# Will this change to a Trainium2 kernel pass its check?

The kernel runs 3 model parts in a row (beit, qwen317, starcoder3) on the 8 cores of one Trainium2 chip. It is written with Tile and Bass and kept as a source tree under src/, which a build step joins into one file. The check builds it, runs it in the instruction-level simulator with the race detector on, and compares the outputs with a reference. The source before the change passes.

## The change

~~~diff
--- a/src/beit/config.py
+++ b/src/beit/config.py
@@ -4,4 +4,5 @@
 ORDER = (3, 4, 0, 1, 2)
 SLOT = {tile: a for a, tile in enumerate(ORDER)}
 EARLY = 2
+GROUPS = ((0, EARLY), (EARLY, TILES))
 
--- a/src/beit/load.py
+++ b/src/beit/load.py
@@ -2,7 +2,7 @@
 from src.beit.config import ORDER, SLOT, TILES
 from src.common.consts import VECS, column
 from src.common.kit import ADD, MUL
-WQKV, BV, TOEP, WO, WUP, FILL, SMALL, WDOWN, END = 2, 8, 9, 10, 12, 13, 17, 24, 25
+WQKV, BV, TOEP, WO, WUP, FILL, SMALL, WDOWN, END = 2, 8, 9, 10, 12, 13, 18, 25, 26
 X = (0, 1, 5, 6, 7)
 SEMS = ("b_pre", "b_ga")
 MIXED = (("a_in", 80),)
--- a/src/beit/mlp.py
+++ b/src/beit/mlp.py
@@ -1,48 +1,47 @@
 from src.beit import load
-from src.beit.config import FT, MT, TILES
-from src.beit.oproj import PIECE, RESIDUAL
+from src.beit.config import EARLY, FT, GROUPS, MT, TILES
+from src.beit.oproj import RESIDUAL
 from src.common import clock, exchange, stream
 from src.common.consts import column
 from src.common.kit import ACT
 SEMS = ("u_m", "u_g", "d_o", "d_ed", "d_ea", "d_sent")
 REMOTE = ("d_in0", "d_in1", "d_in2")
-LOW = 3
-PAIR = (0, 2, 4, 6, 2)
-def up_pe(k):
-    nc, s, h2T = k.nc.tensor, k.sem, k.sb("b_h2T_all")
-    clock.spin(k, 3, 10)
-    stream.landed(k, nc, load.WUP)
-    for p in range(FT // PIECE):
-        nc.wait_ge(s[f"h_in{p}"], exchange.LANDED)
-        if p == 0:
-            nc.wait_ge(s["o_d"], RESIDUAL + 2 * TILES)
-            nc.wait_ge(s["o_a"], 2 + FT // 2)
-        for m in range(MT):
-            for j in range(p * PIECE, (p + 1) * PIECE):
-                for n, (a0, a1) in enumerate(((0, LOW), (LOW, TILES))):
-                    rhs = h2T[:, :, j, a0 * 16 : a1 * 16].rearrange("p r (a q) -> p a r q", q=16)
-                    mm = nc.matmul(k.bank(2 * m + n)[:, 0 : (a1 - a0) * 128], k.sb("b_wup")[:, j, m * 128 : (m + 1) * 128], rhs, start=j == 0, stop=j == FT - 1)
-            if p == FT // PIECE - 1:
-                mm.then_inc(s["u_m"], 1)
-def up_act(k):
-    nc, s = k.nc.scalar, k.sem
+PAIR = (4, 6, 6, 6, 6)
+def up_pe(k, g, after=lambda m: None):
+    nc, s, (lo, hi) = k.nc.tensor, k.sem, GROUPS[g]
+    if g == 0:
+        clock.spin(k, 3, 10)
+        stream.landed(k, nc, load.WUP)
+    nc.wait_ge(s[f"h_in{g}"], exchange.LANDED)
     for m in range(MT):
-        nc.wait_ge(s["u_m"], m + 1)
-        for n, (a0, a1) in enumerate(((0, LOW), (LOW, TILES))):
-            nc.activation(k.sb("b_hidT")[:, m, a0 * 128 : a1 * 128], k.bank(2 * m + n)[:, 0 : (a1 - a0) * 128], ACT.Gelu_apprx_tanh,
-                          bias=column(k, "beit_b_up", m)).then_inc(s["u_g"], 1)
+        if g:
+            nc.wait_ge(s["u_g"], m + 1)
+        for j in range(FT):
+            rhs = k.sb(f"b_h2T_all{g}")[:, :, j, :].rearrange("p r (a q) -> p a r q", q=16)
+            mm = nc.matmul(k.bank(m)[:, 0 : (hi - lo) * 128], k.sb("b_wup")[:, j, m * 128 : (m + 1) * 128], rhs, start=j == 0, stop=j == FT - 1)
+        mm.then_inc(s["u_m"], 1)
+        after(m)
+def up_act(k, g, m0=0, m1=MT):
+    nc, s, (lo, hi) = k.nc.scalar, k.sem, GROUPS[g]
+    for m in range(m0, m1):
+        nc.wait_ge(s["u_m"], MT * g + m + 1)
+        nc.activation(k.sb(f"b_hidT{g}")[:, m, :], k.bank(m)[:, 0 : (hi - lo) * 128], ACT.Gelu_apprx_tanh, bias=column(k, "beit_b_up", m)).then_inc(s["u_g"], 1)
 def down_pe(k, a):
     nc, s = k.nc.tensor, k.sem
+    g = int(a >= EARLY)
+    t = a - GROUPS[g][0]
     if a == 0:
         stream.landed(k, nc, load.WDOWN)
-    if a == TILES - 1:
-        nc.wait_ge(s["d_ed"], 2)
-        nc.wait_ge(s["d_ea"], 2)
-    for n in range(2):
+        nc.wait_ge(s["o_d"], RESIDUAL + 2 * TILES)
+    for n, (beit, qwen) in enumerate((("d_ed", "x_ed"), ("d_ea", "x_ea"))):
+        if a >= EARLY:
+            nc.wait_ge(s[beit], a)
+        if a == TILES - 1:
+            nc.wait_ge(s[qwen], 2)
         for m in range(MT):
-            if a == 0 and n == 0:
-                nc.wait_ge(s["u_g"], 2 * (m + 1))
-            mm = nc.matmul(k.bank(PAIR[a] + n), k.sb("b_hidT")[:, m, a * 128 : (a + 1) * 128], k.sb("b_wdown")[:, m, n * 512 : (n + 1) * 512], start=m == 0, stop=m == MT - 1)
+            if n == 0 and t == 0:
+                nc.wait_ge(s["u_g"], MT * g + m + 1)
+            mm = nc.matmul(k.bank(PAIR[a] + n), k.sb(f"b_hidT{g}")[:, m, t * 128 : (t + 1) * 128], k.sb("b_wdown")[:, m, n * 512 : (n + 1) * 512], start=m == 0, stop=m == MT - 1)
         mm.then_inc(s["d_o"], 1)
 def down_dve(k, a):
     nc, s = k.nc.vector, k.sem
@@ -59,5 +58,5 @@
 def down_pool(k, a):
     k.nc.gpsimd.wait_ge(k.sem["d_ed"], a + 1)
     k.nc.gpsimd.wait_ge(k.sem["d_ea"], a + 1)
-    exchange.scatter(k, k.sb("b_recv")[:, a, :], k.sb("b_part")[:, a, :], "R (S q) f -> S (R q) f", f"d_in{min(a, 2)}", "d_sent")
+    exchange.scatter(k, k.sb("b_recv")[:, a, :], k.sb("b_part")[:, a, :], "R (S q) f -> S (R q) f", f"d_in{min(a, EARLY)}", "d_sent")
 
--- a/src/beit/oproj.py
+++ b/src/beit/oproj.py
@@ -1,5 +1,5 @@
 from src.beit import load
-from src.beit.config import FT, OWN, TILES
+from src.beit.config import FT, GROUPS, OWN, TILES
 from src.common import clock, exchange, stream
 from src.common.consts import column
 from src.common.counts import ROOT_LN2, STAT_LN2
@@ -9,7 +9,6 @@
 QUARTERS, QUARTER = 4, 256
 REMOTE = ("h_in0", "h_in1")
 HALF = FT // 2
-PIECE = 4
 def pe(k):
     nc, s, ident, mixo, h2 = k.nc.tensor, k.sem, k.sb("ident"), k.sb("b_mixo"), k.sb("b_h2")
     clock.spin(k, 5, 10)
@@ -67,9 +66,15 @@
     nc.wait_ge(s["flip"], ROOT_LN2 + 1)
     nc.scalar_tensor_tensor(rs[:, 1:2], mv[:, 0, 0:1], -1.0, rs[:, 0:1], MUL, MUL).then_inc(s["o_d"], 1)
     nc.tensor_scalar(k.sb("b_h2")[:, 0:512], x1[:, 0:512], mv[:, 0, 0:1], rs[:, 0:1], SUB, MUL).then_inc(s["o_d"], 1)
-    nc.wait_ge(s["o_p"], 7)
-    for j in range(HALF):
-        nc.tensor_scalar(k.sb("b_h2T")[:, j, :], k.bank_bf(4)[:, j * OWN : (j + 1) * OWN], column(k, "beit_g_m", j), column(k, "beit_b_m", j), MUL, ADD).then_inc(s["o_d"], 1)
+    nc.wait_ge(s["o_p"], 8)
+    turned = k.bank_bf(4, 2).rearrange("p (h x) -> p h x", h=2)[:, :, 0 : HALF * OWN].rearrange("p h (j t) -> p h j t", t=OWN)
+    for g, (lo, hi) in enumerate(GROUPS):
+        n = 16 * (hi - lo)
+        tmp, out = (k.sb(f"b_h2{name}{g}")[:].rearrange("p (h j) t -> p h j t", h=2) for name in ("s", "T"))
+        gain, bias = (column(k, f"beit_{name}_m", 0, FT).rearrange("p (h j) -> p h j", h=2).unsqueeze(3).to_broadcast([128, 2, HALF, n]) for name in ("g", "b"))
+        nc.tensor_tensor(tmp, turned[:, :, :, 16 * lo : 16 * hi], gain, MUL).then_inc(s["o_d"], 1)
+        nc.wait_ge(s["o_d"], 16 + 2 * g)
+        nc.tensor_tensor(out, tmp, bias, ADD).then_inc(s["o_d"], 1)
     for h in range(2):
         nc.wait_ge(s["o_p"], 9 + h)
         src = k.bank(6 + h)[:, 0 : HALF * OWN].rearrange("p (j a q) -> p a j q", j=HALF, q=16)
@@ -85,14 +90,8 @@
     nc.activation(k.sb("b_rs")[0:OWN, 0:1], k.sb("b_mv")[0:OWN, 0, 1:2], ACT.Sqrt, bias=k.sb("eps6")[0:OWN]).then_inc(s["root"], 1)
     nc.wait_ge(s["o_d"], 14)
     nc.activation(k.sb("b_h2")[:, 512:1024], k.sb("b_x1")[:, 512:1024], ACT.Identity, bias=k.sb("b_rs")[0:OWN, 1:2], scale=k.sb("b_rs")[0:OWN, 0:1]).then_inc(s["o_a"], 1)
-    nc.wait_ge(s["o_p"], 8)
-    for j in range(HALF):
-        nc.activation(k.sb("b_h2T")[:, HALF + j, :], k.bank_bf(5)[:, j * OWN : (j + 1) * OWN], ACT.Identity,
-                      bias=column(k, "beit_b_m", HALF + j), scale=column(k, "beit_g_m", HALF + j)).then_inc(s["o_a"], 1)
 def pool(k):
-    for p in range(FT // PIECE):
-        on_act = p * PIECE // HALF
-        k.nc.gpsimd.wait_ge(k.sem["o_a" if on_act else "o_d"], (p + 1) * PIECE - HALF + 2 if on_act else 15 + (p + 1) * PIECE)
-        at = slice(p * PIECE, (p + 1) * PIECE)
-        exchange.spread(k, k.sb("b_h2T_all")[:, :, at, :], k.sb("b_h2T")[:, at, :], "R p j t -> S p R j t", f"h_in{p}", "h_sent")
+    for g in range(2):
+        k.nc.gpsimd.wait_ge(k.sem["o_d"], 17 + 2 * g)
+        exchange.spread(k, k.sb(f"b_h2T_all{g}")[:], k.sb(f"b_h2T{g}")[:], "R p j t -> S p R j t", f"h_in{g}", "h_sent")
 
--- a/src/beit/plan.py
+++ b/src/beit/plan.py
@@ -13,8 +13,11 @@
                       ("b_pT", (128, 2, 640), BF), ("b_mix", (128, 5, 128), BF), ("b_gb", (128, 2, 8), BF), ("b_g32", (128, 8), F32))
     assert end <= ACTS + 30_720
     ring, _ = stack(ACTS + 30_720, ("b_h", (128, 5, 1024), BF))
-    mlp, _ = stack(ACTS, ("b_h2T_all", (128, 8, 8, 80), BF), ("b_recv", (128, 5, 1024), BF), ("b_part", (128, 5, 1024), BF),
-                   ("b_hidT", (128, 4, 640), BF), ("b_h2", (80, 1024), BF), ("b_h2T", (128, 8, 80), BF))
+    mlp, end = stack(ACTS, ("b_h2T_all0", (128, 8, 8, 32), BF), ("b_h2T_all1", (128, 8, 8, 48), BF), ("b_recv", (128, 5, 1024), BF), ("b_part", (128, 5, 1024), BF),
+                     ("b_hidT1", (128, 4, 384), BF), ("b_hidT0", (128, 4, 256), BF), ("b_h2", (80, 1024), BF), ("b_h2T0", (128, 8, 32), BF), ("b_h2T1", (128, 8, 48), BF),
+                     ("b_ylate", (128, 3, 8, 16), F32))
+    assert end <= ACTS + 40_960
+    scaled = stack(ACTS + 55_296, ("b_h2s0", (128, 8, 32), F32))[0] + stack(ACTS + 56_832, ("b_h2s1", (128, 8, 48), F32))[0]
     keep, end = stack(ACTS + 40_960, ("b_x1", (80, 1024), F32), ("b_xb", (80, 1024), F32), ("b_bo", (80, 1024), BF),
                       ("b_lsa", (80, 1024), BF), ("b_mixo", (80, 1024), BF), ("b_mixT", (128, 8, 80), BF), ("b_bv", (128, 128), BF),
                       ("b_xown", (80, 1024), BF), ("b_bn", (128, 5, 2, 6), F32), ("b_mv", (128, 5, 2), F32), ("b_rs", (128, 5), F32),
@@ -22,5 +25,5 @@
                       ("b_bdl", (128, 8), F32), ("b_lsmT", (128, 8), F32), ("b_xbT", (128, 5, 8, 16), F32), ("b_y0T", (128, 5, 128), BF),
                       ("b_ytmp", (128, 2, 8, 16), F32), ("b_ysq", (128, 2, 128), BF), ("b_y0", (128, 5, 128), BF))
     assert end <= TAIL, end - ACTS
-    return weights + weights2 + packs + folded + first + attn + ring + mlp + keep
+    return weights + weights2 + packs + folded + first + attn + ring + mlp + scaled + keep
 
--- a/src/beit/tail.py
+++ b/src/beit/tail.py
@@ -3,29 +3,32 @@
 from src.common.consts import column
 from src.common.kit import ACT, ADD, MUL
 SEMS = ("t_p", "t_d", "t_a", "t_g", "y_sent")
-SUM = (1, 2, 5, 6, 7)
 REMOTE = ("y_in0", "y_in1", "ss_in0", "ss_in1", "y0_in")
-LAND = (16, 16, 16, 32, 48)
 def reduce_pe(k, a):
     nc, s = k.nc.tensor, k.sem
-    nc.wait_ge(s[f"d_in{min(a, EARLY)}"], LAND[a] if a < EARLY else LAND[TILES - 1])
-    if a == 2:
-        nc.wait_ge(s["d_ed"], 4)
-        nc.wait_ge(s["d_ea"], 4)
-    if a == 4:
-        nc.wait_ge(s["t_a"], 4)
-    for j in range(FT):
-        mm = nc.matmul(bank(k, a)[:, j * 16 : (j + 1) * 16], k.sb("b_recv")[:, a, j * 128 : (j + 1) * 128], k.sb("pick")[:, 0:16], start=True, stop=True)
+    nc.wait_ge(s[f"d_in{a}"], exchange.LANDED)
+    nc.wait_ge(s["d_ea" if a else "d_ed"], 1)
+    rows.add_up(k, k.bank(4 + a), k.sb("b_recv")[:, a, :], FT).then_inc(s["t_p"], 1)
+def late_pe(k):
+    nc, s = k.nc.tensor, k.sem
+    nc.wait_ge(s["d_in2"], (TILES - EARLY) * exchange.LANDED)
+    nc.wait_ge(s["q_un"], 1)
+    for a in range(EARLY, TILES):
+        mm = rows.add_up(k, k.bank(0)[:, (a - EARLY) * 128 : (a - EARLY + 1) * 128], k.sb("b_recv")[:, a, :], FT)
     mm.then_inc(s["t_p"], 1)
-def bank(k, a):
-    return k.bank((0, 1, 6, 7, 5)[a])
+def late_dve(k):
+    nc, s, n = k.nc.vector, k.sem, TILES - EARLY
+    nc.wait_ge(s["t_p"], 5)
+    scale = k.sb("b_lsmT")[:].unsqueeze(1).unsqueeze(3).to_broadcast([128, n, FT, 16])
+    nc.tensor_tensor(k.sb("b_ylate")[:], k.bank(0)[:, 0 : n * 128].rearrange("p (a j q) -> p a j q", a=n, q=16), scale, MUL).then_inc(s["t_d"], 1)
+    nc.wait_ge(s["t_d"], 5)
+    out = k.sb("b_y0T")[:, EARLY:TILES, :].rearrange("p a (j q) -> p a j q", q=16)
+    nc.tensor_tensor(out, k.sb("b_ylate")[:], k.sb("b_xbT")[:, EARLY:TILES, :, :], ADD).then_inc(s["t_d"], 1)
 def reduce_dve(k, a):
-    nc, s, tmp = k.nc.vector, k.sem, k.sb("b_ytmp")[:, a % 2, :, :]
-    nc.wait_ge(s["t_p"], SUM[a])
-    if a >= 2:
-        nc.wait_ge(s["t_d"], 2 * a - 2)
+    nc, s, tmp = k.nc.vector, k.sem, k.sb("b_ytmp")[:, a, :, :]
+    nc.wait_ge(s["t_p"], a + 1)
     scale = k.sb("b_lsmT")[:].unsqueeze(2).to_broadcast([128, FT, 16])
-    nc.tensor_tensor(tmp, bank(k, a)[:, 0:128].rearrange("p (j q) -> p j q", q=16), scale, MUL).then_inc(s["t_d"], 1)
+    nc.tensor_tensor(tmp, k.bank(4 + a)[:, 0:128].rearrange("p (j q) -> p j q", q=16), scale, MUL).then_inc(s["t_d"], 1)
     nc.wait_ge(s["t_d"], 2 * a + 1)
     nc.tensor_tensor(k.sb("b_y0T")[:, a, :], tmp.rearrange("p j q -> p (j q)"), k.sb("b_xbT")[:, a, :, :].rearrange("p j q -> p (j q)"), ADD).then_inc(s["t_d"], 1)
 def square_act(k, a):
@@ -35,7 +38,6 @@
 def square_pe(k, a):
     nc, s = k.nc.tensor, k.sem
     nc.wait_ge(s["t_a"], a + 1)
-    nc.wait_ge(s["d_ea" if a else "d_ed"], 3)
     for j in range(FT):
         mm = nc.matmul(k.bank(4 + a)[0:16, 0:1], k.sb("b_ysq")[:, a, j * 16 : (j + 1) * 16], k.sb("ones")[:, 0:1], start=j == 0, stop=j == FT - 1)
     mm.then_inc(s["t_p"], 1)
@@ -52,21 +54,21 @@
     op.then_inc(s["t_g"], 1)
 def early_pool(k, a):
     k.nc.gpsimd.wait_ge(k.sem["t_g"], a + 1)
-    exchange.spread(k, k.sb("q_h_all")[:, a, :, :], k.sb("b_hg")[:, a, :], "R p t -> S p R t", f"y_in{a}", "y_sent")
+    exchange.spread(k, k.sb(f"q_h_all{a}")[:], k.sb("b_hg")[:, a, :], "R p t -> S p R t", f"y_in{a}", "y_sent")
 def square_pool(k, a):
     k.nc.gpsimd.wait_ge(k.sem["t_a"], a + 3)
     exchange.spread(k, k.sb("q_ss_all")[:, a : a + 1], k.sb("q_ss")[:, a : a + 1], "R q c -> S (R q) c", f"ss_in{a}", "y_sent")
 def rows_pe(k, a):
     nc, s = k.nc.tensor, k.sem
-    nc.wait_ge(s["t_d"], 2 * a + 2)
+    nc.wait_ge(s["t_d"], 2 * a + 2 if a < EARLY else 6)
     nc.wait_ge(s["q_un"], 2)
     if a >= 2:
         nc.wait_ge(s["t_a"], a + 3)
-    nc.transpose(k.bank_bf(a % 2)[:, 0:128], k.sb("b_y0T")[:, a, :], k.sb("ident")[:]).then_inc(s["t_p"], 1)
+    nc.transpose(k.bank_bf(1 + a % 2)[:, 0:128], k.sb("b_y0T")[:, a, :], k.sb("ident")[:]).then_inc(s["t_p"], 1)
 def rows_act(k, a):
     nc, s = k.nc.scalar, k.sem
-    nc.wait_ge(s["t_p"], a + 8)
-    nc.activation(k.sb("b_y0")[:, a, :], k.bank_bf(a % 2)[:, 0:128], ACT.Copy).then_inc(s["t_a"], 1)
+    nc.wait_ge(s["t_p"], a + 6)
+    nc.activation(k.sb("b_y0")[:, a, :], k.bank_bf(1 + a % 2)[:, 0:128], ACT.Copy).then_inc(s["t_a"], 1)
 def rows_pool(k):
     def place(a):
         tile = k.y0_all[ORDER[a] * 128 : ORDER[a] * 128 + 128, :]
--- a/src/common/mlp.py
+++ b/src/common/mlp.py
@@ -10,9 +10,11 @@
     nc.wait_ge(s[f"{M.arrived}{a}"], exchange.LANDED)
     if M.half and a:
         nc.wait_ge(s["p_sent"], M.sent)
+    if not M.half and not a:
+        nc.wait_ge(s["d_sent"], 5 * exchange.SENT)
     for g in range(M.tiles // 4):
         out = k.sb(f"{M.input}{a}")[:, 4 * g : 4 * g + 4, :].rearrange("p j (r q) -> p r j q", q=16)
-        src = k.sb(M.gathered)[:, a, :, 64 * g : 64 * g + 64].rearrange("p r (j q) -> p r j q", q=16)
+        src = k.sb(f"{M.gathered}{a}")[:, :, 64 * g : 64 * g + 64].rearrange("p r (j q) -> p r j q", q=16)
         nc.tensor_copy(out, src).then_inc(s["m_o"], 1)
 def ordered(k, M, a, j):
     if j % 4 == 0:
--- a/src/qwen/attn.py
+++ b/src/qwen/attn.py
@@ -14,7 +14,7 @@
 def scores_pe(k, a):
     nc, s, qkT = k.nc.tensor, k.sem, k.sb("q_qkT")
     nc.wait_ge(s["q_td"], 2 * a + 1)
-    nc.wait_ge(*((s["q_ex"], 2) if a else (s["d_ea"], 5)))
+    nc.wait_ge(*((s["q_ex"], 2) if a else (s["u_g"], 8)))
     for g in range(2):
         ps = k.bank(3)[:, g * 256 : g * 256 + 128 * (a + 1)]
         if a:
--- a/src/qwen/load.py
+++ b/src/qwen/load.py
@@ -2,22 +2,22 @@
 from src.common.kit import MUL
 WQ = FILL
 WKV = WQ + 1
-WO = BEIT_END + 3
+WO = BEIT_END + 2
 WDOWN = WO + 3
 END = WDOWN + 6
-GATE_UP = (WKV + 2, BEIT_END, BEIT_END + 1, BEIT_END + 2, WO + 1, WO + 2)
+GATE_UP = (WKV + 2, WKV + 3, BEIT_END, BEIT_END + 1, WO + 1, WO + 2)
 SEMS = ("q_small_in", "q_gain")
 def gate_up(k, c, n, credits):
     return k.sb("q_wgu")[:, c, :, n * 256 : (n + 1) * 256], rows(k, f"qwen317_w_{('gate', 'up')[n]}")[:, :, c * 256 : (c + 1) * 256], credits
 def first_loads(k):
     out = [(k.sb("q_wqkv")[:, :, lo : lo + n], rows(k, f"qwen317_w_{name}"), None) for name, lo, n in (("q", 0, 256), ("k", 256, 128), ("v", 384, 128))]
-    out.append(gate_up(k, 0, 0, None))
+    out += [gate_up(k, 0, 0, None), gate_up(k, 0, 1, None)]
     assert len(out) == SMALL - FILL
     return out
 def loads(k):
     normed, handed, joined = (("h_in1", 16),), (("y_in1", 16), ("ss_in1", 16)), (("h2_in0", 16),)
-    out = [gate_up(k, 0, 1, MIXED), gate_up(k, 1, 0, MIXED), gate_up(k, 1, 1, normed), (k.sb("q_wo")[:], rows(k, "qwen317_w_o"), normed),
-           gate_up(k, 2, 0, normed), gate_up(k, 2, 1, handed)]
+    out = [gate_up(k, 1, 0, MIXED), gate_up(k, 1, 1, MIXED), (k.sb("q_wo")[:], rows(k, "qwen317_w_o"), normed),
+           gate_up(k, 2, 0, handed), gate_up(k, 2, 1, handed)]
     down = rows(k, "qwen317_w_down")
     out += [(k.sb("q_wdown")[:, m, :], down[:, m, :], handed if m < 3 else joined) for m in range(6)]
     assert len(out) == END - BEIT_END
--- a/src/qwen/oproj.py
+++ b/src/qwen/oproj.py
@@ -17,22 +17,24 @@
     for c in range(c0, c1):
         if a == 0 and c < 2:
             nc.wait_ge(s["q_pe"], 1)
+        if c >= 2:
+            nc.wait_ge(s["d_ea" if c == 3 else "d_ed"], 4 + a)
         for g in range(2):
             mm = nc.matmul(k.bank(4 + c), k.sb("q_mixT")[:, a, g, :], k.sb("q_wo")[:, g, c * 512 : (c + 1) * 512], start=g == 0, stop=g == 1)
         mm.then_inc(s["x_o"], 1)
 def empty_dve(k, a):
     for c in (0, 2):
         k.nc.vector.wait_ge(k.sem["x_o"], 4 * a + c + 1)
-        k.nc.vector.tensor_copy(k.sb("q_part")[:, a, c * 512 : (c + 1) * 512], k.bank(4 + c)).then_inc(k.sem["x_ed"], 1)
+        k.nc.vector.tensor_copy(k.sb("q_opart")[:, a, c * 512 : (c + 1) * 512], k.bank(4 + c)).then_inc(k.sem["x_ed"], 1)
 def empty_act(k, a):
     for c in (1, 3):
         k.nc.scalar.wait_ge(k.sem["x_o"], 4 * a + c + 1)
-        k.nc.scalar.activation(k.sb("q_part")[:, a, c * 512 : (c + 1) * 512], k.bank(4 + c), ACT.Copy).then_inc(k.sem["x_ea"], 1)
+        k.nc.scalar.activation(k.sb("q_opart")[:, a, c * 512 : (c + 1) * 512], k.bank(4 + c), ACT.Copy).then_inc(k.sem["x_ea"], 1)
 def empty_pool(k, a):
     nc, s = k.nc.gpsimd, k.sem
     nc.wait_ge(s["x_ed"], 2 * a + 2)
     nc.wait_ge(s["x_ea"], 2 * a + 2)
-    exchange.scatter(k, k.sb("q_recv_o")[:, a, :], k.sb("q_part")[:, a, :], "R (S q) c -> S (R q) c", f"o_in{a}", "p_sent")
+    exchange.scatter(k, k.sb("q_recv_o")[:, a, :], k.sb("q_opart")[:, a, :], "R (S q) c -> S (R q) c", f"o_in{a}", "p_sent")
 def sum_pe(k, a):
     nc, s = k.nc.tensor, k.sem
     nc.wait_ge(s[f"o_in{a}"], exchange.LANDED)
@@ -69,5 +71,5 @@
     nc.tensor_tensor(rows.tiles(k.sb("q_h2T")[:, a, :]), rows.tiles(k.sb("r_g")[:, a, 0:256]), rows.each_tile(rs, FT), MUL).then_inc(s["x_d"], 1)
 def norm_pool(k, a):
     k.nc.gpsimd.wait_ge(k.sem["x_d"], 3 * a + 3)
-    exchange.spread(k, k.sb("q_h2_all")[:, a, :, :], k.sb("q_h2T")[:, a, :], "R p c -> S p R c", f"h2_in{a}", "sent")
+    exchange.spread(k, k.sb(f"q_h2_all{a}")[:], k.sb("q_h2T")[:, a, :], "R p c -> S p R c", f"h2_in{a}", "sent")
 
--- a/src/qwen/plan.py
+++ b/src/qwen/plan.py
@@ -6,25 +6,23 @@
     weights, end = stack(W2, ("q_wqkv", (128, 16, 512), BF), ("q_wo", (128, 2, 2048), BF), ("q_wgu", (128, 3, 16, 512), BF), ("q_wdown", (128, 6, 2048), BF))
     assert end == ACTS
     early, end = stack(TAIL, ("q_ss", (16, 2), F32), ("q_ss_all", (128, 2), F32), ("q_cs", (128, 2, 2, 64), BF), ("q_gn", (128, 2, 128), BF))
-    attn, end = stack(ACTS + 20_480, ("q_un", (128, 2, 512), F32), ("q_rope", (128, 4, 3, 64), F32), ("q_qk", (128, 2, 3, 128), BF), ("q_qkT", (128, 2, 3, 128), BF))
-    assert end == ACTS + 30_720
-    attn2, end = stack(ACTS + 34_816, ("q_junk", (128, 3, 128), BF), ("q_v", (128, 2, 128), BF), ("q_p", (128, 2, 2, 256), BF), ("q_pT", (128, 2, 4, 128), BF),
-                       ("q_small", (128, 64), F32))
-    assert end <= ACTS + 40_960
+    attn, end = stack(W1, ("q_hT0", (128, 16, 128), BF), ("q_hT1", (128, 16, 128), BF), ("q_un", (128, 2, 512), F32), ("q_rope", (128, 4, 3, 64), F32),
+                      ("q_qk", (128, 2, 3, 128), BF), ("q_qkT", (128, 2, 3, 128), BF), ("q_junk", (128, 3, 128), BF), ("q_v", (128, 2, 128), BF), ("q_p", (128, 2, 2, 256), BF),
+                      ("q_pT", (128, 2, 4, 128), BF), ("q_small", (128, 64), F32))
+    assert end <= W1 + 27_136
+    attn2, _ = stack(W1, ("q_opart", (128, 2, 2048), BF))
     attn3, end = stack(ACTS + 45_568, ("b_hg", (128, 2, 256), BF), ("q_mixT", (128, 2, 2, 128), BF))
     attn4, end = stack(ACTS + 49_152, ("q_tab", (128, 2, 4, 3, 64), F32))
     gains, _ = stack(ACTS + 56_064, ("q_gnrow", (1, 256), BF))
-    recv, end = stack(W1 + 35_328, ("q_recv_o", (128, 2, 2048), BF))
-    assert end == W2
+    wide = [row for name in ("q_h_all", "q_h2_all") for row in stack(ACTS, (f"{name}0", (128, 8, 256), BF))[0] + stack(ACTS + 33_792, (f"{name}1", (128, 8, 256), BF))[0]]
+    recv, _ = stack(ACTS + 4_096, ("q_recv_o", (128, 2, 2048), BF))
     recv2, _ = stack(W2, ("q_recv", (128, 2, 2048), BF))
-    wide, _ = stack(ACTS, ("q_h_all", (128, 2, 8, 256), BF), ("q_h2_all", (128, 2, 8, 256), BF))
-    turned = stack(ACTS + 8_192, ("q_hT0", (128, 16, 128), BF))[0] + stack(ACTS + 30_720, ("q_hT1", (128, 16, 128), BF))[0]
-    inputs, _ = stack(ACTS + 28_672, ("q_hx0", (128, 16, 128), BF), ("q_hx1", (128, 16, 128), BF))
+    inputs = stack(ACTS + 20_480, ("q_hx0", (128, 16, 128), BF))[0] + stack(ACTS + 26_624, ("q_hx1", (128, 16, 128), BF))[0]
     tok, _ = stack(TAIL + 64, ("m_tok", (128, 2, 256), BF))
-    part, _ = stack(ACTS, ("q_part", (128, 2, 2048), BF))
+    part, _ = stack(ACTS + 12_288, ("q_part", (128, 2, 2048), BF))
     acts, end = stack(ACTS + 40_960, ("q_x1T", (128, 2, 256), F32), ("q_h2T", (128, 2, 256), BF), ("q_y1T", (128, 2, 384), BF), ("q_y1", (128, 2, 256), BF),
                       *mlp.ROWS, ("r_sq", (128, 2, 256), F32), ("r_g", (128, 2, 384), F32), ("r_tok", (128, 2, 64), F32), ("r_rs", (128, 2, 16), F32),
                       ("s_mom", (128, 2, 48), F32), ("s_h", (128, 2, 384), BF))
     assert end <= ACTS + 58_880, end - ACTS
-    return weights + early + attn + attn2 + attn3 + attn4 + gains + recv + recv2 + wide + turned + inputs + tok + part + acts
+    return weights + early + attn + attn2 + attn3 + attn4 + gains + recv + recv2 + wide + inputs + tok + part + acts
 
--- a/src/qwen/qkv.py
+++ b/src/qwen/qkv.py
@@ -8,11 +8,9 @@
 def order_dve(k, a):
     nc = k.nc.vector
     nc.wait_ge(k.sem[f"y_in{a}"], exchange.LANDED)
-    if a:
-        nc.wait_ge(k.sem["d_o"], 10)
     for g in range(4):
         out = k.sb(f"q_hT{a}")[:, 4 * g : 4 * g + 4, :].rearrange("p j (r q) -> p r j q", q=16)
-        src = k.sb("q_h_all")[:, a, :, 64 * g : 64 * g + 64].rearrange("p r (j q) -> p r j q", q=16)
+        src = k.sb(f"q_h_all{a}")[:, :, 64 * g : 64 * g + 64].rearrange("p r (j q) -> p r j q", q=16)
         nc.tensor_copy(out, src).then_inc(k.sem["q_gd"], 1)
 def pe(k, a, j0, j1):
     nc, s = k.nc.tensor, k.sem
@@ -27,7 +25,6 @@
         mm.then_inc(s["q_qkv"], 1)
 def root_act(k, a):
     nc, s, small = k.nc.scalar, k.sem, k.sb("q_small")
-    nc.wait_ge(s["h_sent"], 2 * exchange.SENT)
     nc.wait_ge(s[f"ss_in{a}"], exchange.LANDED)
     nc.activation(small[:, RS + a : RS + a + 1], k.sb("q_ss_all")[:, a : a + 1], ACT.Sqrt, bias=k.sb("eps6")[:], scale=1.0 / 1024).then_inc(s["root"], 1)
 def root_dve(k, a):
@@ -38,7 +35,6 @@
     nc, s, small = k.nc.scalar, k.sem, k.sb("q_small")
     nc.wait_ge(s["flip"], ROOT_QIN + a + 1)
     nc.wait_ge(s["q_qkv"], a + 1)
-    nc.wait_ge(s["d_sent"], 5 * exchange.SENT)
     nc.activation(k.sb("q_un")[:, a, :], k.bank(a), ACT.Copy, scale=small[:, RS + a : RS + a + 1]).then_inc(s["q_un"], 1)
     nc.wait_ge(s["q_un"], a + 1)
     for h in range(3):
--- a/src/sections/first.py
+++ b/src/sections/first.py
@@ -21,33 +21,34 @@
     consts.pe(k, 2)
     q_load.gains_pe(k)
     b_oproj.pe(k)
-    b_mlp.up_pe(k)
-    for a in range(5):
-        b_mlp.down_pe(k, a)
-        if a in (2, 3):
-            b_tail.reduce_pe(k, a - 2)
-        if a in (3, 4):
-            b_tail.square_pe(k, a - 3)
+    b_mlp.up_pe(k, 0)
+    b_mlp.down_pe(k, 0)
+    b_mlp.down_pe(k, 1)
+    b_mlp.up_pe(k, 1, lambda m: m % 2 and b_tail.reduce_pe(k, m // 2))
+    b_tail.square_pe(k, 0)
+    b_tail.square_pe(k, 1)
+    b_mlp.down_pe(k, 2)
     q_qkv.pe(k, 0, 0, 16)
-    for a in (2, 3, 4):
-        b_tail.reduce_pe(k, a)
     q_qkv.pe(k, 1, 0, 8)
     q_attn.turn_pe(k, 0)
     q_qkv.pe(k, 1, 8, 12)
     q_attn.scores_pe(k, 0)
     q_qkv.pe(k, 1, 12, 16)
+    b_mlp.down_pe(k, 3)
     q_attn.weights_pe(k, 0)
     q_attn.mix_pe(k, 0)
     q_oproj.pe(k, 0, 0, 2)
     q_attn.turn_pe(k, 1)
     q_oproj.pe(k, 0, 2, 4)
     q_attn.scores_pe(k, 1)
+    b_mlp.down_pe(k, 4)
     q_attn.weights_pe(k, 1)
     q_attn.mix_pe(k, 1)
     q_oproj.sum_pe(k, 0)
     q_oproj.pe(k, 1, 0, 2)
     q_oproj.square_pe(k, 0)
     q_oproj.pe(k, 1, 2, 4)
+    b_tail.late_pe(k)
     for a in range(5):
         b_tail.rows_pe(k, a)
 def act(k):
@@ -56,21 +57,26 @@
     b_ln1.act(k)
     b_attn.act(k)
     b_oproj.act(k)
-    b_mlp.up_act(k)
-    for a in range(5):
-        b_mlp.down_act(k, a)
-        if a in (2, 3):
-            b_tail.square_act(k, a - 2)
-        if a in (3, 4):
-            b_tail.square_out(k, a - 3)
+    b_mlp.up_act(k, 0)
+    b_mlp.down_act(k, 0)
+    b_mlp.down_act(k, 1)
+    b_mlp.up_act(k, 1, 0, 2)
+    b_tail.square_act(k, 0)
+    b_mlp.up_act(k, 1, 2, 4)
+    b_tail.square_act(k, 1)
+    b_tail.square_out(k, 0)
+    b_tail.square_out(k, 1)
     k.warm("Sqrt", 5)
+    b_mlp.down_act(k, 2)
     q_qkv.root_act(k, 0)
     q_qkv.root_act(k, 1)
     q_qkv.empty_act(k, 0)
     q_attn.soft_act(k, 0)
+    b_mlp.down_act(k, 3)
     q_qkv.empty_act(k, 1)
     q_oproj.empty_act(k, 0)
     q_attn.soft_act(k, 1)
+    b_mlp.down_act(k, 4)
     k.warm("Sqrt", 2)
     q_oproj.rows_act(k, 0)
     q_oproj.empty_act(k, 1)
@@ -87,11 +93,12 @@
     b_load.small_dve(k)
     q_load.gains_dve(k)
     b_oproj.dve(k)
-    for a in range(5):
-        b_mlp.down_dve(k, a)
-        if a in (2, 3):
-            b_tail.reduce_dve(k, a - 2)
-            b_tail.gain_dve(k, a - 2)
+    b_mlp.down_dve(k, 0)
+    b_mlp.down_dve(k, 1)
+    for a in (0, 1):
+        b_tail.reduce_dve(k, a)
+        b_tail.gain_dve(k, a)
+    b_mlp.down_dve(k, 2)
     q_qkv.order_dve(k, 0)
     q_qkv.order_dve(k, 1)
     q_qkv.root_dve(k, 0)
@@ -99,21 +106,22 @@
     q_qkv.rotate_dve(k, 0)
     q_attn.turn_dve(k, 0)
     q_attn.soft_dve(k, 0)
-    for a in (2, 3, 4):
-        b_tail.reduce_dve(k, a)
     q_attn.norm_dve(k, 0)
     q_attn.weights_dve(k, 0)
     q_attn.mix_dve(k, 0)
+    b_mlp.down_dve(k, 3)
     q_qkv.rotate_dve(k, 1)
     q_oproj.empty_dve(k, 0)
     q_attn.turn_dve(k, 1)
     q_attn.soft_dve(k, 1)
+    b_mlp.down_dve(k, 4)
     q_attn.norm_dve(k, 1)
     q_attn.weights_dve(k, 1)
     q_attn.mix_dve(k, 1)
     q_oproj.rows_dve(k, 0)
     q_oproj.norm_dve(k, 0)
     q_oproj.empty_dve(k, 1)
+    b_tail.late_dve(k)
 def pool(k):
     consts.pool(k)
     b_fold.scale_pool(k)
@@ -121,15 +129,18 @@
     b_oproj.residual_pool(k)
     b_oproj.pool(k)
     q_load.tables_pool(k)
-    for a in range(5):
-        b_mlp.down_pool(k, a)
-        if a in (2, 3):
-            b_tail.early_pool(k, a - 2)
-        if a in (3, 4):
-            b_tail.square_pool(k, a - 3)
+    b_mlp.down_pool(k, 0)
+    b_mlp.down_pool(k, 1)
+    b_tail.early_pool(k, 0)
+    b_tail.early_pool(k, 1)
+    b_tail.square_pool(k, 0)
+    b_tail.square_pool(k, 1)
+    b_mlp.down_pool(k, 2)
     q_qkv.value_pool(k, 0)
     q_qkv.value_pool(k, 1)
+    b_mlp.down_pool(k, 3)
     q_oproj.empty_pool(k, 0)
+    b_mlp.down_pool(k, 4)
     q_oproj.norm_pool(k, 0)
     q_oproj.empty_pool(k, 1)
 def sp(k):
--- a/src/star/load.py
+++ b/src/star/load.py
@@ -2,18 +2,15 @@
 from src.common.mlp import CHUNK, CHUNKS
 from src.qwen.load import END as QWEN_END
 WUP = QWEN_END
-LATE = WUP + CHUNKS
-BUP = LATE + 1
+BUP = WUP + CHUNKS
 BDOWN = BUP + 1
 WDOWN = BDOWN + 1
 END = WDOWN + 2 * CHUNKS
-LAST = 23
 def loads(k):
     out, up = [], rows(k, "starcoder3_w_up")
     for c in range(CHUNKS):
         at = slice(c * CHUNK, (c + 1) * CHUNK)
-        out.append((k.sb("s_wup")[:, 0:LAST, at], up[:, 0:LAST, at], (("u_m", 4), ("h2_in0", 16))))
-    out.append((k.sb("s_wup")[:, LAST, :], up[:, LAST, :], (("x_p", 3),)))
+        out.append((k.sb("s_wup")[:, :, at], up[:, :, at], (("x_o", 8), ("p_sent", 32), ("h2_in1", 16))))
     out.append((k.sb("s_bup")[0:1, :], k.ins["starcoder3_b_up"][:].unsqueeze(0), (("m_o", 8),)))
     bias = k.ins["starcoder3_b_down"][:].rearrange("(j c) -> j c", j=8)
     out.append((k.sb("s_bd")[:], bias.unsqueeze(1).to_broadcast([8, 16, 384]), None))
--- a/src/star/mlp.py
+++ b/src/star/mlp.py
@@ -15,7 +15,6 @@
     nc, s, a, c, n = k.nc.tensor, k.sem, u // CHUNKS, u % CHUNKS, M.unit + u
     if a == 0:
         stream.landed(k, nc, load.WUP + c)
-        stream.landed(k, nc, load.LATE)
     if u == 0:
         stream.landed(k, nc, load.BUP)
     nc.wait_ge(s["m_h"], n - 1)
--- a/src/star/norm.py
+++ b/src/star/norm.py
@@ -88,5 +88,5 @@
     nc.tensor_tensor(rows.tiles(h), rows.tiles(g), rows.each_token(column(k, "starcoder3_b_m", 0, FT), FT), ADD).then_inc(s["f_d"], 1)
 def norm_pool(k, a):
     k.nc.gpsimd.wait_ge(k.sem["f_d"], 9 * a + 9)
-    exchange.spread(k, k.sb("s_h_all")[:, a, :, :], k.sb("s_h")[:, a, :], "R p c -> S p R c", f"h3_in{a}", "sent")
+    exchange.spread(k, k.sb(f"s_h_all{a}")[:], k.sb("s_h")[:, a, :], "R p c -> S p R c", f"h3_in{a}", "sent")
 
--- a/src/star/plan.py
+++ b/src/star/plan.py
@@ -10,8 +10,9 @@
     down, _ = stack(W2 + 24_576, ("s_wdown", (128, 6, 3072), BF))
     outs, end = stack(W2 + 73_728, ("y2_sb0", (128, 8, 384), BF), ("y2_sb1", (128, 8, 384), BF))
     assert end <= ACTS
-    wide, end = stack(ACTS + 16_384, ("s_h_all", (128, 2, 8, 384), BF), ("s_part", (128, 2, 3072), BF))
-    assert end == ACTS + 40_960
-    inputs = stack(ACTS + 8_192, ("s_hx0", (128, 24, 128), BF), ("s_bup", (1, 768), BF))[0] + stack(ACTS, ("s_hx1", (128, 24, 128), BF))[0]
-    return up + recv + down + outs + wide + inputs
+    part, end = stack(W2 + 61_440, ("s_part", (128, 2, 3072), BF))
+    assert end == W2 + 73_728
+    wide, _ = stack(ACTS + 20_480, ("s_h_all0", (128, 8, 384), BF), ("s_h_all1", (128, 8, 384), BF))
+    inputs = stack(ACTS, ("s_hx0", (128, 24, 128), BF), ("s_bup", (1, 768), BF))[0] + stack(ACTS + 12_288, ("s_hx1", (128, 24, 128), BF))[0]
+    return up + recv + down + outs + part + wide + inputs
 
~~~

## Review

The change moves many tiles, so the first question is where the memory regions W1, W2, ACTS and TAIL lie, and which files place tiles with stack.

~~~text
$ grep -rnE 'stack\(|ACTS =|TAIL =|W1 =|W2 =|W1,|TAIL,' src
src/qwen/plan.py:4:from src.common.layout import ACTS, TAIL, W1, W2
src/qwen/plan.py:6:    weights, end = stack(W2, ("q_wqkv", (128, 16, 512), BF), ("q_wo", (128, 2, 2048), BF), ("q_wgu", (128, 3, 16, 512), BF), ("q_wdown", (128, 6, 2048), BF))
src/qwen/plan.py:8:    early, end = stack(TAIL, ("q_ss", (16, 2), F32), ("q_ss_all", (128, 2), F32), ("q_cs", (128, 2, 2, 64), BF), ("q_gn", (128, 2, 128), BF))
src/qwen/plan.py:9:    attn, end = stack(ACTS + 20_480, ("q_un", (128, 2, 512), F32), ("q_rope", (128, 4, 3, 64), F32), ("q_qk", (128, 2, 3, 128), BF), ("q_qkT", (128, 2, 3, 128), BF))
src/qwen/plan.py:11:    attn2, end = stack(ACTS + 34_816, ("q_junk", (128, 3, 128), BF), ("q_v", (128, 2, 128), BF), ("q_p", (128, 2, 2, 256), BF), ("q_pT", (128, 2, 4, 128), BF),
src/qwen/plan.py:14:    attn3, end = stack(ACTS + 45_568, ("b_hg", (128, 2, 256), BF), ("q_mixT", (128, 2, 2, 128), BF))
src/qwen/plan.py:15:    attn4, end = stack(ACTS + 49_152, ("q_tab", (128, 2, 4, 3, 64), F32))
src/qwen/plan.py:16:    gains, _ = stack(ACTS + 56_064, ("q_gnrow", (1, 256), BF))
src/qwen/plan.py:17:    recv, end = stack(W1 + 35_328, ("q_recv_o", (128, 2, 2048), BF))
src/qwen/plan.py:19:    recv2, _ = stack(W2, ("q_recv", (128, 2, 2048), BF))
src/qwen/plan.py:20:    wide, _ = stack(ACTS, ("q_h_all", (128, 2, 8, 256), BF), ("q_h2_all", (128, 2, 8, 256), BF))
src/qwen/plan.py:21:    turned = stack(ACTS + 8_192, ("q_hT0", (128, 16, 128), BF))[0] + stack(ACTS + 30_720, ("q_hT1", (128, 16, 128), BF))[0]
src/qwen/plan.py:22:    inputs, _ = stack(ACTS + 28_672, ("q_hx0", (128, 16, 128), BF), ("q_hx1", (128, 16, 128), BF))
src/qwen/plan.py:23:    tok, _ = stack(TAIL + 64, ("m_tok", (128, 2, 256), BF))
src/qwen/plan.py:24:    part, _ = stack(ACTS, ("q_part", (128, 2, 2048), BF))
src/qwen/plan.py:25:    acts, end = stack(ACTS + 40_960, ("q_x1T", (128, 2, 256), F32), ("q_h2T", (128, 2, 256), BF), ("q_y1T", (128, 2, 384), BF), ("q_y1", (128, 2, 256), BF),
src/main.py:43:        rows, end = arena.stack(CONSTS, *consts.rows())
src/main.py:44:        assert end <= W1, end
src/common/arena.py:17:def stack(offset, *rows):
src/common/layout.py:2:W1 = 3_328
src/common/layout.py:3:W2 = W1 + 43_520
src/common/layout.py:4:ACTS = W2 + 98_304
src/common/layout.py:5:TAIL = ACTS + 66_176
src/beit/plan.py:3:from src.common.layout import ACTS, TAIL, W1
src/beit/plan.py:5:    weights, _ = stack(W1, ("b_toep", (128, 2, 1152), BF), ("b_wqkv", (128, 3, 8, 128), BF), ("b_wo", (128, 8, 1024), BF),
src/beit/plan.py:7:    folded, _ = stack(W1 + 35_328, ("b_wf", (128, 3, 8, 128), BF), ("b_bvb", (128, 128), F32), ("b_vrow", (1, 128), F32), ("b_one", (1, 128), F32),
src/beit/plan.py:9:    weights2, _ = stack(ACTS + 40_960, ("b_p", (128, 3, 640), BF))
src/beit/plan.py:10:    packs, _ = stack(ACTS + 55_296, ("vec_rows0", (128, 128), BF), ("vec_rows1", (128, 128), BF), ("vec_rows2", (128, 128), BF))
src/beit/plan.py:11:    first, _ = stack(ACTS, ("b_x", (128, 5, 1024), BF), ("b_hT", (128, 8, 640), BF))
src/beit/plan.py:12:    attn, end = stack(ACTS + 20_480, ("b_qT", (128, 2, 640), BF), ("b_kT", (128, 640), BF), ("b_v", (128, 5, 128), BF),
src/beit/plan.py:15:    ring, _ = stack(ACTS + 30_720, ("b_h", (128, 5, 1024), BF))
src/beit/plan.py:16:    mlp, _ = stack(ACTS, ("b_h2T_all", (128, 8, 8, 80), BF), ("b_recv", (128, 5, 1024), BF), ("b_part", (128, 5, 1024), BF),
src/beit/plan.py:18:    keep, end = stack(ACTS + 40_960, ("b_x1", (80, 1024), F32), ("b_xb", (80, 1024), F32), ("b_bo", (80, 1024), BF),
src/beit/plan.py:24:    assert end <= TAIL, end - ACTS
src/star/plan.py:3:from src.common.layout import ACTS, W1, W2
src/star/plan.py:5:    up, end = stack(W1, ("s_wup", (128, 24, 768), BF), ("s_bd", (128, 384), BF), ("s_res", (128, 2, 384), F32),
src/star/plan.py:8:    recv, end = stack(W2 + 8_192, ("s_recv", (128, 2, 3072), BF), ("s_y2", (128, 2, 384), BF), ("s_t", (128, 2, 256), F32))
src/star/plan.py:10:    down, _ = stack(W2 + 24_576, ("s_wdown", (128, 6, 3072), BF))
src/star/plan.py:11:    outs, end = stack(W2 + 73_728, ("y2_sb0", (128, 8, 384), BF), ("y2_sb1", (128, 8, 384), BF))
src/star/plan.py:13:    wide, end = stack(ACTS + 16_384, ("s_h_all", (128, 2, 8, 384), BF), ("s_part", (128, 2, 3072), BF))
(41 lines in all)
~~~

The grep showed the regions: W1 = 3,328, W2 = W1+43,520, ACTS = W2+98,304, TAIL = ACTS+66,176, with stacks in the beit, qwen and star plans. Which widths do the tiles of src/beit/plan.py have, and what lies in W1, where the change puts the qwen attention tiles and q_opart?

~~~text
$ cat -n src/beit/plan.py | sed -n '1,26p'
1	from src.common.arena import stack
2	from src.common.kit import BF, F32
3	from src.common.layout import ACTS, TAIL, W1
4	def plan():
5	    weights, _ = stack(W1, ("b_toep", (128, 2, 1152), BF), ("b_wqkv", (128, 3, 8, 128), BF), ("b_wo", (128, 8, 1024), BF),
6	                       ("b_wup", (128, 8, 512), BF), ("b_wdown", (128, 4, 1024), BF))
7	    folded, _ = stack(W1 + 35_328, ("b_wf", (128, 3, 8, 128), BF), ("b_bvb", (128, 128), F32), ("b_vrow", (1, 128), F32), ("b_one", (1, 128), F32),
8	                      ("b_kb", (128, 1), F32))
9	    weights2, _ = stack(ACTS + 40_960, ("b_p", (128, 3, 640), BF))
10	    packs, _ = stack(ACTS + 55_296, ("vec_rows0", (128, 128), BF), ("vec_rows1", (128, 128), BF), ("vec_rows2", (128, 128), BF))
11	    first, _ = stack(ACTS, ("b_x", (128, 5, 1024), BF), ("b_hT", (128, 8, 640), BF))
12	    attn, end = stack(ACTS + 20_480, ("b_qT", (128, 2, 640), BF), ("b_kT", (128, 640), BF), ("b_v", (128, 5, 128), BF),
13	                      ("b_pT", (128, 2, 640), BF), ("b_mix", (128, 5, 128), BF), ("b_gb", (128, 2, 8), BF), ("b_g32", (128, 8), F32))
14	    assert end <= ACTS + 30_720
15	    ring, _ = stack(ACTS + 30_720, ("b_h", (128, 5, 1024), BF))
16	    mlp, _ = stack(ACTS, ("b_h2T_all", (128, 8, 8, 80), BF), ("b_recv", (128, 5, 1024), BF), ("b_part", (128, 5, 1024), BF),
17	                   ("b_hidT", (128, 4, 640), BF), ("b_h2", (80, 1024), BF), ("b_h2T", (128, 8, 80), BF))
18	    keep, end = stack(ACTS + 40_960, ("b_x1", (80, 1024), F32), ("b_xb", (80, 1024), F32), ("b_bo", (80, 1024), BF),
19	                      ("b_lsa", (80, 1024), BF), ("b_mixo", (80, 1024), BF), ("b_mixT", (128, 8, 80), BF), ("b_bv", (128, 128), BF),
20	                      ("b_xown", (80, 1024), BF), ("b_bn", (128, 5, 2, 6), F32), ("b_mv", (128, 5, 2), F32), ("b_rs", (128, 5), F32),
21	                      ("b_nmax", (128, 10), F32), ("b_sum", (128, 10), F32), ("b_rec", (128, 10), F32), ("b_q8", (128, 1), F32),
22	                      ("b_bdl", (128, 8), F32), ("b_lsmT", (128, 8), F32), ("b_xbT", (128, 5, 8, 16), F32), ("b_y0T", (128, 5, 128), BF),
23	                      ("b_ytmp", (128, 2, 8, 16), F32), ("b_ysq", (128, 2, 128), BF), ("b_y0", (128, 5, 128), BF))
24	    assert end <= TAIL, end - ACTS
25	    return weights + weights2 + packs + folded + first + attn + ring + mlp + keep
~~~

The page gave widths: b_wdown lies at W1+35,328 to W1+43,520, and b_h2s0 falls on b_mixT and b_h2s1 on b_xown. Open hazards: the scratch over these tiles, the o_d count behind RESIDUAL, bank reuse, p_sent, s_wup over W1. How does src/beit/oproj.py count and read?

~~~text
$ cat -n src/beit/oproj.py | sed -n '1,80p'
1	from src.beit import load
2	from src.beit.config import FT, OWN, TILES
3	from src.common import clock, exchange, stream
4	from src.common.consts import column
5	from src.common.counts import ROOT_LN2, STAT_LN2
6	from src.common.kit import ACT, ADD, MUL, SUB
7	SEMS = ("o_p", "o_d", "o_a", "o_xb", "h_sent")
8	RESIDUAL = 19
9	QUARTERS, QUARTER = 4, 256
10	REMOTE = ("h_in0", "h_in1")
11	HALF = FT // 2
12	PIECE = 4
13	def pe(k):
14	    nc, s, ident, mixo, h2 = k.nc.tensor, k.sem, k.sb("ident"), k.sb("b_mixo"), k.sb("b_h2")
15	    clock.spin(k, 5, 10)
16	    nc.wait_ge(s["a_in"], exchange.LANDED * TILES)
17	    turn(nc, (k.bank_bf(0), k.bank_bf(1)), mixo, ident, s["o_p"])
18	    nc.wait_ge(s["o_d"], 1)
19	    nc.wait_ge(s["o_a"], 1)
20	    for n in range(QUARTERS):
21	        for j in range(FT):
22	            if n == 0 and j % HALF == 0:
23	                stream.landed(k, nc, load.WO + j // HALF)
24	            mm = nc.matmul(quarter(k, n), k.sb("b_mixT")[:, j, :], k.sb("b_wo")[:, j, n * QUARTER : (n + 1) * QUARTER], start=j == 0, stop=j == FT - 1)
25	        mm.then_inc(s["o_p"], 1)
26	    turn(nc, (k.bank_bf(4), k.bank_bf(5)), h2, ident, s["o_p"], ((s["o_d"], 15), (s["o_a"], 2)))
27	    nc.wait_ge(s["o_d"], 12)
28	    for j in range(FT):
29	        t = nc.transpose(k.bank(6 + j // HALF)[:, j % HALF * OWN : (j % HALF + 1) * OWN], k.sb("b_x1")[:, j * 128 : (j + 1) * 128], k.sb("ident32")[0:OWN, 0:OWN])
30	        if j % HALF == HALF - 1:
31	            t.then_inc(s["o_p"], 1)
32	def quarter(k, n):
33	    return k.bank(n)[0:OWN, 0:QUARTER]
34	def residual_pool(k):
35	    nc, s, xb = k.nc.gpsimd, k.sem["o_xb"], k.sb("b_xb")
36	    nc.wait_ge(k.sem["l_ve"], TILES)
37	    for n in range(7):
38	        stream.landed(k, nc, load.SMALL + n)
39	    nc.tensor_tensor(xb[:], k.sb("b_bo")[:], k.sb("b_lsa")[:], MUL).then_inc(s, 1)
40	    nc.wait_ge(s, 1)
41	    nc.tensor_tensor(xb[:], xb[:], k.sb("b_xown")[:], ADD).then_inc(s, 1)
42	def turn(nc, banks, src, ident, done, ready=None):
43	    for j in range(FT):
44	        if ready and j % HALF == 0:
45	            nc.wait_ge(*ready[j // HALF])
46	        t = nc.transpose(banks[j // HALF][:, j % HALF * OWN : (j % HALF + 1) * OWN], src[:, j * 128 : (j + 1) * 128], ident[0:OWN, 0:OWN])
47	        if j % HALF == HALF - 1:
48	            t.then_inc(done, 1)
49	def dve(k):
50	    nc, s, x1, xb = k.nc.vector, k.sem, k.sb("b_x1"), k.sb("b_xb")
51	    bn, mv, rs = k.sb("b_bn")[0:OWN], k.sb("b_mv")[0:OWN], k.sb("b_rs")[0:OWN]
52	    nc.wait_ge(s["o_p"], 1)
53	    nc.tensor_copy(k.sb("b_mixT")[:, 0:HALF, :], k.bank_bf(0)[:, 0 : HALF * OWN].rearrange("p (j t) -> p j t", t=OWN)).then_inc(s["o_d"], 1)
54	    nc.wait_ge(s["o_xb"], 2)
55	    for n in range(QUARTERS):
56	        at = slice(n * QUARTER, (n + 1) * QUARTER)
57	        nc.wait_ge(s["o_p"], 3 + n)
58	        nc.tensor_tensor(x1[:, at], quarter(k, n), k.sb("b_lsa")[:, at], MUL).then_inc(s["o_d"], 1)
59	        nc.wait_ge(s["o_d"], 3 * n + 2)
60	        nc.tensor_tensor(x1[:, at], x1[:, at], xb[:, at], ADD).then_inc(s["o_d"], 1)
61	        nc.wait_ge(s["o_d"], 3 * n + 3)
62	        nc.bn_stats(out=bn[:, n // 2, n % 2, :], in_=x1[:, at]).then_inc(s["o_d"], 1)
63	    nc.wait_ge(s["o_d"], 13)
64	    nc.bn_aggr(out=mv[:, 0, :], in_=bn[:, 0:2, :, :].rearrange("p a b c -> p (a b) c")).then_inc(s["stat"], 1)
65	    nc.wait_ge(s["root"], ROOT_LN2 + 1)
66	    nc.reciprocal(rs[:, 0:1], rs[:, 0:1]).then_inc(s["flip"], 1)
67	    nc.wait_ge(s["flip"], ROOT_LN2 + 1)
68	    nc.scalar_tensor_tensor(rs[:, 1:2], mv[:, 0, 0:1], -1.0, rs[:, 0:1], MUL, MUL).then_inc(s["o_d"], 1)
69	    nc.tensor_scalar(k.sb("b_h2")[:, 0:512], x1[:, 0:512], mv[:, 0, 0:1], rs[:, 0:1], SUB, MUL).then_inc(s["o_d"], 1)
70	    nc.wait_ge(s["o_p"], 7)
71	    for j in range(HALF):
72	        nc.tensor_scalar(k.sb("b_h2T")[:, j, :], k.bank_bf(4)[:, j * OWN : (j + 1) * OWN], column(k, "beit_g_m", j), column(k, "beit_b_m", j), MUL, ADD).then_inc(s["o_d"], 1)
73	    for h in range(2):
74	        nc.wait_ge(s["o_p"], 9 + h)
75	        src = k.bank(6 + h)[:, 0 : HALF * OWN].rearrange("p (j a q) -> p a j q", j=HALF, q=16)
76	        out = k.sb("b_xbT")[:, :, h * HALF : (h + 1) * HALF, :]
77	        for a in range(TILES):
78	            bias = k.sb("b_bdl")[:, h * HALF : (h + 1) * HALF].unsqueeze(2).to_broadcast([128, HALF, 16])
79	            nc.tensor_tensor(out[:, a, :, :], src[:, a, :, :], bias, ADD).then_inc(s["o_d"], 1)
80	def act(k):
~~~

In the shared MLP the change adds a wait on d_sent under not M.half and not a, and makes q_part and q_opart separate tiles. What does src/common/mlp.py wait for before it writes inputs and partial sums?

~~~text
$ cat -n src/common/mlp.py | sed -n '1,80p'
1	from src.common import exchange, stream
2	from src.common.kit import ACT, BF
3	CHUNKS, CHUNK = 3, 256
4	SEMS = ("m_o", "m_u", "m_s", "m_h", "m_t", "m_e", "m_d", "m_ed", "m_ea", "p_sent")
5	REMOTE = ("p_in0", "p_in1", "p_in2", "p_in3", "p_last")
6	ROWS = [("m_hid", (128, 2, 6, 128), BF), ("m_silu", (128, 2, CHUNK), BF)]
7	FIRST_BANK = 2
8	def order_dve(k, M, a):
9	    nc, s = k.nc.vector, k.sem
10	    nc.wait_ge(s[f"{M.arrived}{a}"], exchange.LANDED)
11	    if M.half and a:
12	        nc.wait_ge(s["p_sent"], M.sent)
13	    for g in range(M.tiles // 4):
14	        out = k.sb(f"{M.input}{a}")[:, 4 * g : 4 * g + 4, :].rearrange("p j (r q) -> p r j q", q=16)
15	        src = k.sb(M.gathered)[:, a, :, 64 * g : 64 * g + 64].rearrange("p r (j q) -> p r j q", q=16)
16	        nc.tensor_copy(out, src).then_inc(s["m_o"], 1)
17	def ordered(k, M, a, j):
18	    if j % 4 == 0:
19	        k.nc.tensor.wait_ge(k.sem["m_o"], M.order + M.tiles // 4 * a + j // 4 + 1)
20	def turn_pe(k, M, u):
21	    nc, s, n, a = k.nc.tensor, k.sem, M.unit + u, u // CHUNKS
22	    nc.wait_ge(s["m_h"], n + 1)
23	    nc.wait_ge(s["m_e"], n)
24	    if u % CHUNKS == 0:
25	        nc.wait_ge(s["m_ed"], (M.first + M.chunks * a) // 2)
26	    for m in range(2):
27	        t = nc.transpose(k.bank_bf(4)[:, m * 128 : (m + 1) * 128], k.sb("m_tok")[:, n % 2, m * 128 : (m + 1) * 128], k.sb("ident")[:])
28	    t.then_inc(s["m_t"], 1)
29	def turn_dve(k, M, u):
30	    nc, s, n, a, c = k.nc.vector, k.sem, M.unit + u, u // CHUNKS, u % CHUNKS
31	    nc.wait_ge(s["m_t"], n + 1)
32	    if c == 0 and M.half:
33	        nc.wait_ge(s["m_d"], M.before * (a + 1))
34	    nc.tensor_copy(k.sb("m_hid")[:, a, 2 * c : 2 * c + 2, :], k.bank_bf(4)[:, 0:CHUNK].rearrange("p (m t) -> p m t", m=2)).then_inc(s["m_e"], 1)
35	def down_pe(k, M, a, last_turn):
36	    nc, s = k.nc.tensor, k.sem
37	    for c in range(M.chunks):
38	        n = M.first + M.chunks * a + c
39	        if c >= 4:
40	            nc.wait_ge(s["m_ea" if c % 2 else "m_ed"], (n - 4) // 2 + 1)
41	        elif c == 0 and n:
42	            nc.wait_ge(s["m_ed"], n // 2)
43	            nc.wait_ge(s["m_ea"], n // 2)
44	        for m in range(6):
45	            if c == 0 and a == 0:
46	                stream.landed(k, nc, M.down_load + m)
47	            if c == 0 and m == 0:
48	                nc.wait_ge(s["m_e"], M.unit + CHUNKS * a + 2)
49	            if c == 0 and m == 4:
50	                last_turn()
51	                nc.wait_ge(s["m_e"], M.unit + CHUNKS * (a + 1))
52	            bank = FIRST_BANK if c == 0 else 4 + c % 4
53	            mm = nc.matmul(k.bank(bank), k.sb("m_hid")[:, a, m, :], k.sb(M.down)[:, m, c * 512 : (c + 1) * 512], start=m == 0, stop=m == 5)
54	        mm.then_inc(s["m_d"], 1)
55	def down_dve(k, M, a):
56	    empty(k, k.nc.vector, M, a, 0)
57	def down_act(k, M, a):
58	    empty(k, k.nc.scalar, M, a, 1)
59	def empty(k, engine, M, a, odd):
60	    s = k.sem
61	    if M.sent:
62	        engine.wait_ge(s["p_sent"], M.sent)
63	    for c in range(odd, M.chunks, 2):
64	        engine.wait_ge(s["m_d"], M.first + M.chunks * a + c + 1)
65	        out, ps = k.sb(M.part)[:, a, c * 512 : (c + 1) * 512], k.bank(4 + c % 4 if c else FIRST_BANK)
66	        if odd:
67	            engine.activation(out, ps, ACT.Copy).then_inc(s["m_ea"], 1)
68	        else:
69	            engine.tensor_copy(out, ps).then_inc(s["m_ed"], 1)
70	def down_pool_in_two(k, M, a):
71	    nc, s, n, half = k.nc.gpsimd, k.sem, M.first + M.chunks * a, M.chunks // 2
72	    for lo, hi, landed in ((0, half, f"p_in{M.half + a}"), (half, M.chunks, "p_last")):
73	        nc.wait_ge(s["m_ed"], n // 2 + (hi + 1) // 2)
74	        nc.wait_ge(s["m_ea"], n // 2 + hi // 2)
75	        at = slice(lo * 512, hi * 512)
76	        exchange.scatter(k, k.sb(M.recv)[:, a, at], k.sb(M.part)[:, a, at], "R (S q) c -> S (R q) c", landed, "p_sent")
77	def down_pool(k, M, a):
78	    nc, s, n = k.nc.gpsimd, k.sem, M.first + M.chunks * (a + 1)
79	    nc.wait_ge(s["m_ed"], n // 2)
80	    nc.wait_ge(s["m_ea"], n // 2)
~~~

RESIDUAL is 19 and o_d reaches 19 before the ten residual adds in either version, so that count holds; M.half selects the new d_sent wait. Who uses p_sent, d_sent, u_m, u_g and o_a, and what are SENT and LANDED?

~~~text
$ grep -rnE 'p_sent|d_sent|"u_m"|"u_g"|"o_a"|SENT =|LANDED =|def bank|def add_up|sent=|half=|h_sent|Mlp\(|namedtuple|gathered' src
src/qwen/mlp.py:7:    arrived, gathered, input, tiles, order = "h2_in", "q_h2_all", "q_hx", FT, 0
src/qwen/qkv.py:30:    nc.wait_ge(s["h_sent"], 2 * exchange.SENT)
src/qwen/qkv.py:41:    nc.wait_ge(s["d_sent"], 5 * exchange.SENT)
src/qwen/oproj.py:35:    exchange.scatter(k, k.sb("q_recv_o")[:, a, :], k.sb("q_part")[:, a, :], "R (S q) c -> S (R q) c", f"o_in{a}", "p_sent")
src/sections/fourth.py:5:SENDS = {"a_sent": 5, "h_sent": 2, "d_sent": 5, "y_sent": 4, "p_sent": 7, "sent": 4}
src/sections/fourth.py:13:    exchange.first_waits(k, sp, {"y2_in1": 1}, sent=9)
src/common/kit.py:17:    def bank(self, b, n=1):
src/common/kit.py:19:    def bank_bf(self, b, n=1):
src/common/mlp.py:4:SEMS = ("m_o", "m_u", "m_s", "m_h", "m_t", "m_e", "m_d", "m_ed", "m_ea", "p_sent")
src/common/mlp.py:12:        nc.wait_ge(s["p_sent"], M.sent)
src/common/mlp.py:15:        src = k.sb(M.gathered)[:, a, :, 64 * g : 64 * g + 64].rearrange("p r (j q) -> p r j q", q=16)
src/common/mlp.py:62:        engine.wait_ge(s["p_sent"], M.sent)
src/common/mlp.py:76:        exchange.scatter(k, k.sb(M.recv)[:, a, at], k.sb(M.part)[:, a, at], "R (S q) c -> S (R q) c", landed, "p_sent")
src/common/mlp.py:81:    exchange.scatter(k, k.sb(M.recv)[:, a, :], k.sb(M.part)[:, a, :], "R (S q) c -> S (R q) c", f"p_in{M.half + a}", "p_sent")
src/common/rows.py:1:def add_up(k, ps, recv, tiles):
src/common/exchange.py:3:LANDED, SENT = 16, 16
src/common/exchange.py:18:def first_waits(k, engine, landed, sent=0):
src/beit/tail.py:20:def bank(k, a):
src/beit/mlp.py:7:SEMS = ("u_m", "u_g", "d_o", "d_ed", "d_ea", "d_sent")
src/beit/mlp.py:19:            nc.wait_ge(s["o_a"], 2 + FT // 2)
src/beit/mlp.py:26:                mm.then_inc(s["u_m"], 1)
src/beit/mlp.py:30:        nc.wait_ge(s["u_m"], m + 1)
src/beit/mlp.py:33:                          bias=column(k, "beit_b_up", m)).then_inc(s["u_g"], 1)
src/beit/mlp.py:44:                nc.wait_ge(s["u_g"], 2 * (m + 1))
src/beit/mlp.py:62:    exchange.scatter(k, k.sb("b_recv")[:, a, :], k.sb("b_part")[:, a, :], "R (S q) f -> S (R q) f", f"d_in{min(a, 2)}", "d_sent")
src/beit/attn.py:42:def banks(k, u):
src/beit/oproj.py:7:SEMS = ("o_p", "o_d", "o_a", "o_xb", "h_sent")
src/beit/oproj.py:19:    nc.wait_ge(s["o_a"], 1)
src/beit/oproj.py:26:    turn(nc, (k.bank_bf(4), k.bank_bf(5)), h2, ident, s["o_p"], ((s["o_d"], 15), (s["o_a"], 2)))
src/beit/oproj.py:83:    nc.activation(k.sb("b_mixT")[:, HALF:FT, :], k.bank_bf(1)[:, 0 : HALF * OWN].rearrange("p (j t) -> p j t", t=OWN), ACT.Copy).then_inc(s["o_a"], 1)
src/beit/oproj.py:87:    nc.activation(k.sb("b_h2")[:, 512:1024], k.sb("b_x1")[:, 512:1024], ACT.Identity, bias=k.sb("b_rs")[0:OWN, 1:2], scale=k.sb("b_rs")[0:OWN, 0:1]).then_inc(s["o_a"], 1)
src/beit/oproj.py:91:                      bias=column(k, "beit_b_m", HALF + j), scale=column(k, "beit_g_m", HALF + j)).then_inc(s["o_a"], 1)
src/beit/oproj.py:95:        k.nc.gpsimd.wait_ge(k.sem["o_a" if on_act else "o_d"], (p + 1) * PIECE - HALF + 2 if on_act else 15 + (p + 1) * PIECE)
src/beit/oproj.py:97:        exchange.spread(k, k.sb("b_h2T_all")[:, :, at, :], k.sb("b_h2T")[:, at, :], "R p j t -> S p R j t", f"h_in{p}", "h_sent")
src/star/mlp.py:10:    arrived, gathered, input, tiles, order = "h3_in", "s_h_all", "s_hx", FT, 8
src/star/load.py:15:        out.append((k.sb("s_wup")[:, 0:LAST, at], up[:, 0:LAST, at], (("u_m", 4), ("h2_in0", 16))))
~~~

The load indices SMALL and END of src/beit/load.py shift under the change, and LATE is removed. Which lines map a load index to a queue, semaphore or credit?

~~~text
$ grep -rnE . src/common/stream.py
1:from src.common.sems import RING
2:RUN = 512
3:def names():
4:    return [f"ring{n}" for n in range(RING)]
5:def issue(k, loads, first, first_short=1 << 30):
6:    sp = k.nc.sync
7:    for n, (out, src, credit) in enumerate(loads, first):
8:        if n >= RING:
9:            sp.wait_ge(k.sem[f"ring{n % RING}"], 16 * (n // RING))
10:        long = n >= first_short and len(src.shape) == 2 and src.shape[1] > RUN
11:        for name, count in credit or ():
12:            sp.wait_ge(k.sem[name], count)
13:        sp.dma_start(out=out, in_=src, max_dma_last_dim=RUN if long else None).then_inc(k.sem[f"ring{n % RING}"], 16)
14:def landed(k, engine, n):
15:    engine.wait_ge(k.sem[f"ring{n % RING}"], 16 * (n // RING + 1))
~~~

Banks 0 to 3 pass from up_pe to q_qkv.pe and the attention, and the wait on d_o in order_dve is dropped. How do the steps of src/qwen/attn.py use the banks and which counts do they wait for?

~~~text
$ cat -n src/qwen/attn.py | sed -n '1,80p'
1	from src.common.kit import ACT, ADD, FREE, MAX, MUL
2	from src.qwen.config import DH, SCALE
3	from src.qwen.qkv import FR, FS
4	SEMS = ("q_tab", "q_t", "q_td", "q_s", "q_sd", "q_ex", "q_nd", "q_pt", "q_pe", "q_mm", "q_me")
5	MX, SUM = 20, 28
6	def turn_pe(k, a):
7	    nc, s = k.nc.tensor, k.sem
8	    nc.wait_ge(s["q_rot"], 7 * a + 7)
9	    if a:
10	        nc.wait_ge(s["q_td"], 1)
11	    for h in range(3):
12	        t = nc.transpose(k.bank_bf(2)[:, h * 128 : (h + 1) * 128], k.sb("q_qk")[:, a, h, :], k.sb("ident")[:])
13	    t.then_inc(s["q_t"], 1)
14	def scores_pe(k, a):
15	    nc, s, qkT = k.nc.tensor, k.sem, k.sb("q_qkT")
16	    nc.wait_ge(s["q_td"], 2 * a + 1)
17	    nc.wait_ge(*((s["q_ex"], 2) if a else (s["d_ea"], 5)))
18	    for g in range(2):
19	        ps = k.bank(3)[:, g * 256 : g * 256 + 128 * (a + 1)]
20	        if a:
21	            nc.matmul(ps[:, 0:128], qkT[:, a, g, :], qkT[:, 0, 2, :], start=True, stop=True)
22	        diag = ps[:, a * 128 : (a + 1) * 128]
23	        nc.matmul(diag, k.sb("ident")[:], k.sb("mask")[:], start=True, stop=False)
24	        mm = nc.matmul(diag, qkT[:, a, g, :], qkT[:, a, 2, :], start=False, stop=True)
25	    mm.then_inc(s["q_s"], 1)
26	def weights_pe(k, a):
27	    nc, s = k.nc.tensor, k.sem
28	    nc.wait_ge(s["q_nd"], 3 * a + 3)
29	    if a:
30	        nc.wait_ge(s["x_ed"], 1)
31	    for g in range(2):
32	        for c in range(a + 1):
33	            at = (g * (a + 1) + c) * 128
34	            t = nc.transpose(k.bank_bf(4)[:, at : at + 128], k.sb("q_p")[:, a, g, c * 128 : (c + 1) * 128], k.sb("ident")[:])
35	    t.then_inc(s["q_pt"], 1)
36	def mix_pe(k, a):
37	    nc, s = k.nc.tensor, k.sem
38	    nc.wait_ge(s["q_pe"], a + 1)
39	    nc.wait_ge(s["q_v"], a + 1)
40	    if a:
41	        nc.wait_ge(s["x_ea"], 1)
42	    for g in range(2):
43	        for c in range(a + 1):
44	            mm = nc.matmul(k.bank(5)[:, g * 128 : (g + 1) * 128], k.sb("q_v")[:, c, :], k.sb("q_pT")[:, a, g * (a + 1) + c, :], start=c == 0, stop=c == a)
45	    mm.then_inc(s["q_mm"], 1)
46	def turn_dve(k, a):
47	    nc, s = k.nc.vector, k.sem
48	    nc.wait_ge(s["q_t"], a + 1)
49	    nc.tensor_copy(k.sb("q_qkT")[:, a, :, :], k.bank_bf(2)[:, 0:384].rearrange("p (h t) -> p h t", h=3)).then_inc(s["q_td"], 1)
50	    small = k.sb("q_small")
51	    nc.tensor_scalar(small[:, FS + 2 * a : FS + 2 * a + 2], small[:, FR + 4 * a : FR + 4 * a + 2], SCALE, 0.0, MUL, ADD).then_inc(s["q_td"], 1)
52	def soft_dve(k, a):
53	    nc, s, small = k.nc.vector, k.sem, k.sb("q_small")
54	    mx = small[:, MX + 2 * a : MX + 2 * a + 2]
55	    nc.wait_ge(s["q_s"], a + 1)
56	    nc.tensor_reduce(mx, k.bank(3)[:, 0:512].rearrange("p (g r) -> p g r", g=2)[:, :, 0 : 128 * (a + 1)], axis=FREE, op=MAX, negate=True).then_inc(s["q_sd"], 1)
57	    nc.wait_ge(s["q_sd"], 2 * a + 1)
58	    nc.wait_ge(s["q_td"], 2 * a + 2)
59	    nc.tensor_tensor(mx, mx, small[:, FS + 2 * a : FS + 2 * a + 2], MUL).then_inc(s["q_sd"], 1)
60	def soft_act(k, a):
61	    nc, s, small = k.nc.scalar, k.sem, k.sb("q_small")
62	    nc.wait_ge(s["q_sd"], 2 * a + 2)
63	    for g in range(2):
64	        n = 2 * a + g
65	        nc.activation(k.sb("q_p")[:, a, g, 0 : 128 * (a + 1)], k.bank(3)[:, g * 256 : g * 256 + 128 * (a + 1)], ACT.Exp, bias=small[:, MX + n : MX + n + 1],
66	                      scale=small[:, FS + n : FS + n + 1], accum_out=small[:, SUM + n : SUM + n + 1]).then_inc(s["q_ex"], 1)
67	def norm_dve(k, a):
68	    nc, s, small = k.nc.vector, k.sem, k.sb("q_small")
69	    tot = small[:, SUM + 2 * a : SUM + 2 * a + 2]
70	    nc.wait_ge(s["q_ex"], 2 * a + 2)
71	    nc.reciprocal(tot, tot).then_inc(s["q_nd"], 1)
72	    nc.wait_ge(s["q_nd"], 3 * a + 1)
73	    for g in range(2):
74	        p = k.sb("q_p")[:, a, g, 0 : 128 * (a + 1)]
75	        nc.tensor_scalar(p, p, tot[:, g : g + 1], 0.0, MUL, ADD).then_inc(s["q_nd"], 1)
76	def weights_dve(k, a):
77	    nc, s, n = k.nc.vector, k.sem, 2 * (a + 1)
78	    nc.wait_ge(s["q_pt"], a + 1)
79	    nc.tensor_copy(k.sb("q_pT")[:, a, 0:n, :], k.bank_bf(4)[:, 0 : n * 128].rearrange("p (n t) -> p n t", n=n)).then_inc(s["q_pe"], 1)
80	def mix_dve(k, a):
~~~

Bank reuse also concerns the output projection and late_pe in bank 0: which banks do src/qwen/oproj.py's sum_pe, square_pe and pe write, and who has read them before?

~~~text
$ cat -n src/qwen/oproj.py | sed -n '1,75p'
1	from src.common import exchange, rows, stream
2	from src.common.consts import column
3	from src.common.counts import ROOT_QMLP, STAT_QMLP
4	from src.common.kit import ACT, ADD, FREE, MUL
5	from src.qwen import load
6	from src.qwen.config import D, FT
7	SEMS = ("x_o", "x_ed", "x_ea", "x_p", "x_d", "x_sq")
8	REMOTE = ("o_in0", "o_in1", "h2_in0", "h2_in1")
9	def pe(k, a, c0=0, c1=4):
10	    nc, s = k.nc.tensor, k.sem
11	    if a == 0 and c0 == 0:
12	        stream.landed(k, nc, load.WO)
13	    nc.wait_ge(s["q_me"], a + 1)
14	    if a:
15	        nc.wait_ge(s["x_ed"], 2)
16	        nc.wait_ge(s["x_ea"], 2)
17	    for c in range(c0, c1):
18	        if a == 0 and c < 2:
19	            nc.wait_ge(s["q_pe"], 1)
20	        for g in range(2):
21	            mm = nc.matmul(k.bank(4 + c), k.sb("q_mixT")[:, a, g, :], k.sb("q_wo")[:, g, c * 512 : (c + 1) * 512], start=g == 0, stop=g == 1)
22	        mm.then_inc(s["x_o"], 1)
23	def empty_dve(k, a):
24	    for c in (0, 2):
25	        k.nc.vector.wait_ge(k.sem["x_o"], 4 * a + c + 1)
26	        k.nc.vector.tensor_copy(k.sb("q_part")[:, a, c * 512 : (c + 1) * 512], k.bank(4 + c)).then_inc(k.sem["x_ed"], 1)
27	def empty_act(k, a):
28	    for c in (1, 3):
29	        k.nc.scalar.wait_ge(k.sem["x_o"], 4 * a + c + 1)
30	        k.nc.scalar.activation(k.sb("q_part")[:, a, c * 512 : (c + 1) * 512], k.bank(4 + c), ACT.Copy).then_inc(k.sem["x_ea"], 1)
31	def empty_pool(k, a):
32	    nc, s = k.nc.gpsimd, k.sem
33	    nc.wait_ge(s["x_ed"], 2 * a + 2)
34	    nc.wait_ge(s["x_ea"], 2 * a + 2)
35	    exchange.scatter(k, k.sb("q_recv_o")[:, a, :], k.sb("q_part")[:, a, :], "R (S q) c -> S (R q) c", f"o_in{a}", "p_sent")
36	def sum_pe(k, a):
37	    nc, s = k.nc.tensor, k.sem
38	    nc.wait_ge(s[f"o_in{a}"], exchange.LANDED)
39	    if a == 0:
40	        nc.wait_ge(s["q_ex"], 4)
41	    else:
42	        nc.wait_ge(s["root"], ROOT_QMLP + 1)
43	    rows.add_up(k, k.bank(3), k.sb("q_recv_o")[:, a, :], FT).then_inc(s["x_p"], 1)
44	def square_pe(k, a):
45	    nc, s = k.nc.tensor, k.sem
46	    nc.wait_ge(s["stat"], STAT_QMLP + a + 1)
47	    nc.matmul(k.bank(3)[:, 256:272], k.sb("ones32")[:].to_broadcast([128, 128]), k.sb("r_tok")[:, a, 0:16], start=True, stop=True).then_inc(s["x_p"], 1)
48	def rows_dve(k, a):
49	    nc, s, x1 = k.nc.vector, k.sem, k.sb("q_x1T")[:, a, :]
50	    nc.wait_ge(s["x_p"], 2 * a + 1)
51	    y0 = k.sb("b_y0T")[:, a, :].unsqueeze(1).to_broadcast([128, 2, 128])
52	    nc.tensor_tensor(x1.rearrange("p (n c) -> p n c", n=2), k.bank(3)[:, 0:256].rearrange("p (n c) -> p n c", n=2), y0, ADD).then_inc(s["x_d"], 1)
53	    nc.wait_ge(s["x_d"], 3 * a + 1)
54	    gain = rows.each_token(column(k, "qwen317_g_m", 0, FT), FT)
55	    nc.tensor_tensor(rows.tiles(k.sb("r_g")[:, a, 0:256]), rows.tiles(x1), gain, MUL).then_inc(s["x_d"], 1)
56	    nc.wait_ge(s["x_sq"], a + 1)
57	    nc.tensor_reduce(k.sb("r_tok")[:, a, 0:16], rows.by_token(k.sb("r_sq")[:, a, :]), axis=FREE, op=ADD).then_inc(s["stat"], 1)
58	def rows_act(k, a):
59	    nc, s = k.nc.scalar, k.sem
60	    nc.wait_ge(s["x_d"], 3 * a + 1)
61	    nc.activation(k.sb("r_sq")[:, a, :], k.sb("q_x1T")[:, a, :], ACT.Square).then_inc(s["x_sq"], 1)
62	    nc.wait_ge(s["x_p"], 2 * a + 2)
63	    nc.activation(k.sb("r_rs")[:, a, :], k.bank(3)[:, 256:272], ACT.Sqrt, bias=k.sb("eps6")[:], scale=1.0 / D).then_inc(s["root"], 1)
64	def norm_dve(k, a):
65	    nc, s, rs = k.nc.vector, k.sem, k.sb("r_rs")[:, a, :]
66	    nc.wait_ge(s["root"], ROOT_QMLP + a + 1)
67	    nc.reciprocal(rs, rs).then_inc(s["flip"], 1)
68	    nc.wait_ge(s["flip"], ROOT_QMLP + a + 1)
69	    nc.tensor_tensor(rows.tiles(k.sb("q_h2T")[:, a, :]), rows.tiles(k.sb("r_g")[:, a, 0:256]), rows.each_tile(rs, FT), MUL).then_inc(s["x_d"], 1)
70	def norm_pool(k, a):
71	    k.nc.gpsimd.wait_ge(k.sem["x_d"], 3 * a + 3)
72	    exchange.spread(k, k.sb("q_h2_all")[:, a, :, :], k.sb("q_h2T")[:, a, :], "R p c -> S p R c", f"h2_in{a}", "sent")
~~~

The engine orders decide the deadlock question. In which order do the engines run the remaining steps of src/sections/first.py before the change, and what does sp issue there?

~~~text
$ cat -n src/sections/first.py | sed -n '76,150p'
76	    q_oproj.empty_act(k, 1)
77	    for a in range(5):
78	        b_tail.rows_act(k, a)
79	def dve(k):
80	    consts.dve(k)
81	    b_ln1.zeros_dve(k)
82	    b_ln1.dve(k)
83	    b_attn.dve(k)
84	    consts.vecs_dve(k, 1)
85	    consts.vecs_dve(k, 2)
86	    consts.dve_late(k)
87	    b_load.small_dve(k)
88	    q_load.gains_dve(k)
89	    b_oproj.dve(k)
90	    for a in range(5):
91	        b_mlp.down_dve(k, a)
92	        if a in (2, 3):
93	            b_tail.reduce_dve(k, a - 2)
94	            b_tail.gain_dve(k, a - 2)
95	    q_qkv.order_dve(k, 0)
96	    q_qkv.order_dve(k, 1)
97	    q_qkv.root_dve(k, 0)
98	    q_qkv.root_dve(k, 1)
99	    q_qkv.rotate_dve(k, 0)
100	    q_attn.turn_dve(k, 0)
101	    q_attn.soft_dve(k, 0)
102	    for a in (2, 3, 4):
103	        b_tail.reduce_dve(k, a)
104	    q_attn.norm_dve(k, 0)
105	    q_attn.weights_dve(k, 0)
106	    q_attn.mix_dve(k, 0)
107	    q_qkv.rotate_dve(k, 1)
108	    q_oproj.empty_dve(k, 0)
109	    q_attn.turn_dve(k, 1)
110	    q_attn.soft_dve(k, 1)
111	    q_attn.norm_dve(k, 1)
112	    q_attn.weights_dve(k, 1)
113	    q_attn.mix_dve(k, 1)
114	    q_oproj.rows_dve(k, 0)
115	    q_oproj.norm_dve(k, 0)
116	    q_oproj.empty_dve(k, 1)
117	def pool(k):
118	    consts.pool(k)
119	    b_fold.scale_pool(k)
120	    b_attn.pool(k)
121	    b_oproj.residual_pool(k)
122	    b_oproj.pool(k)
123	    q_load.tables_pool(k)
124	    for a in range(5):
125	        b_mlp.down_pool(k, a)
126	        if a in (2, 3):
127	            b_tail.early_pool(k, a - 2)
128	        if a in (3, 4):
129	            b_tail.square_pool(k, a - 3)
130	    q_qkv.value_pool(k, 0)
131	    q_qkv.value_pool(k, 1)
132	    q_oproj.empty_pool(k, 0)
133	    q_oproj.norm_pool(k, 0)
134	    q_oproj.empty_pool(k, 1)
135	def sp(k):
136	    stream.issue(k, b_load.first_loads(k), 0)
137	    stream.issue(k, q_load.first_loads(k), b_load.FILL)
138	    consts.loads(k, k.nc.sync, 1)
139	    consts.loads(k, k.nc.sync, 2)
140	    q_load.small_sp(k)
141	    stream.issue(k, b_load.loads(k, k.nc.sync.partition_id()), b_load.SMALL)
142	    stream.issue(k, q_load.loads(k), b_load.END, b_load.END)
~~~

Banks 3 to 7 are ordered by q_ex, q_nd, x_ed, x_ea, d_ed and d_ea, among other counts, and residual, ring and o_d counts hold. Does anything outside still wait on an old t_d or t_p total or name a renamed tile, and what are M.sent, add_up, bank_bf and the tail imports?

~~~text
$ grep -rnE '"t_[pd]"|q_part|"[qs]_h2?_all|^RING|sent *=|, sent|sent, |part, |return self|^from src.*(rows|exchange)|^ +mm = .*pick|^    return mm|b_h2T|import.*PIECE' src
src/qwen/mlp.py:7:    arrived, gathered, input, tiles, order = "h2_in", "q_h2_all", "q_hx", FT, 0
src/qwen/mlp.py:8:    down, down_load, part, recv = "q_wdown", load.WDOWN, "q_part", "q_recv"
src/qwen/mlp.py:9:    unit, half, first, chunks, sent = 0, 0, 0, 4, 32
src/qwen/plan.py:20:    wide, _ = stack(ACTS, ("q_h_all", (128, 2, 8, 256), BF), ("q_h2_all", (128, 2, 8, 256), BF))
src/qwen/plan.py:24:    part, _ = stack(ACTS, ("q_part", (128, 2, 2048), BF))
src/qwen/load.py:1:from src.beit.load import END as BEIT_END, FILL, MIXED, SMALL, rows
src/qwen/qkv.py:1:from src.common import exchange, stream
src/qwen/qkv.py:15:        src = k.sb("q_h_all")[:, a, :, 64 * g : 64 * g + 64].rearrange("p r (j q) -> p r j q", q=16)
src/qwen/oproj.py:1:from src.common import exchange, rows, stream
src/qwen/oproj.py:26:        k.nc.vector.tensor_copy(k.sb("q_part")[:, a, c * 512 : (c + 1) * 512], k.bank(4 + c)).then_inc(k.sem["x_ed"], 1)
src/qwen/oproj.py:30:        k.nc.scalar.activation(k.sb("q_part")[:, a, c * 512 : (c + 1) * 512], k.bank(4 + c), ACT.Copy).then_inc(k.sem["x_ea"], 1)
src/qwen/oproj.py:35:    exchange.scatter(k, k.sb("q_recv_o")[:, a, :], k.sb("q_part")[:, a, :], "R (S q) c -> S (R q) c", f"o_in{a}", "p_sent")
src/qwen/oproj.py:72:    exchange.spread(k, k.sb("q_h2_all")[:, a, :, :], k.sb("q_h2T")[:, a, :], "R p c -> S p R c", f"h2_in{a}", "sent")
src/sections/third.py:1:from src.common import exchange, mlp
src/sections/fourth.py:1:from src.common import exchange
src/sections/fourth.py:13:    exchange.first_waits(k, sp, {"y2_in1": 1}, sent=9)
src/sections/second.py:2:from src.common import exchange, mlp, stream
src/common/kit.py:14:        return self.arena.tensors[name]
src/common/kit.py:18:        return self.arena.psum[:, b * 512 : (b + n) * 512]
src/common/kit.py:20:        return self.bank(b, n).bitcast(BF)
src/common/mlp.py:1:from src.common import exchange, stream
src/common/rows.py:3:        mm = k.nc.tensor.matmul(ps[:, n * 16 : (n + 1) * 16], recv[:, n * 128 : (n + 1) * 128], k.sb("pick")[:], start=True, stop=True)
src/common/rows.py:4:    return mm
src/common/exchange.py:6:def spread(k, out, src, pattern, landed, sent, **sizes):
src/common/exchange.py:8:def scatter(k, out, src, pattern, landed, sent, **sizes):
src/common/exchange.py:18:def first_waits(k, engine, landed, sent=0):
src/common/exchange.py:22:            engine.wait_ge(k.sem["first_sent"], sent * ENGINES[rank])
src/common/sems.py:1:RING = 6
src/beit/tail.py:2:from src.common import exchange, rows
src/beit/tail.py:5:SEMS = ("t_p", "t_d", "t_a", "t_g", "y_sent")
src/beit/tail.py:18:        mm = nc.matmul(bank(k, a)[:, j * 16 : (j + 1) * 16], k.sb("b_recv")[:, a, j * 128 : (j + 1) * 128], k.sb("pick")[:, 0:16], start=True, stop=True)
src/beit/tail.py:19:    mm.then_inc(s["t_p"], 1)
src/beit/tail.py:24:    nc.wait_ge(s["t_p"], SUM[a])
src/beit/tail.py:26:        nc.wait_ge(s["t_d"], 2 * a - 2)
src/beit/tail.py:28:    nc.tensor_tensor(tmp, bank(k, a)[:, 0:128].rearrange("p (j q) -> p j q", q=16), scale, MUL).then_inc(s["t_d"], 1)
src/beit/tail.py:29:    nc.wait_ge(s["t_d"], 2 * a + 1)
src/beit/tail.py:30:    nc.tensor_tensor(k.sb("b_y0T")[:, a, :], tmp.rearrange("p j q -> p (j q)"), k.sb("b_xbT")[:, a, :, :].rearrange("p j q -> p (j q)"), ADD).then_inc(s["t_d"], 1)
src/beit/tail.py:33:    nc.wait_ge(s["t_d"], 2 * a + 2)
src/beit/tail.py:41:    mm.then_inc(s["t_p"], 1)
src/beit/tail.py:44:    nc.wait_ge(s["t_p"], a + 3)
(64 lines in all)
~~~

p_sent at 32 gates the s_wup loads over q_opart. Can qwen partial sums reach that count, that is, which value does M.sent have in src/qwen/mlp.py?

~~~text
$ cat -n src/qwen/mlp.py | sed -n '1,60p'
1	from src.common import stream
2	from src.common.kit import ACT, MUL
3	from src.common.mlp import CHUNK, CHUNKS, ordered
4	from src.qwen import load
5	from src.qwen.config import FT
6	class M:
7	    arrived, gathered, input, tiles, order = "h2_in", "q_h2_all", "q_hx", FT, 0
8	    down, down_load, part, recv = "q_wdown", load.WDOWN, "q_part", "q_recv"
9	    unit, half, first, chunks, sent = 0, 0, 0, 4, 32
10	def up_pe(k, u, halfway=None):
11	    nc, s, a, c = k.nc.tensor, k.sem, u // CHUNKS, u % CHUNKS
12	    if a == 0:
13	        stream.landed(k, nc, load.GATE_UP[2 * c])
14	        stream.landed(k, nc, load.GATE_UP[2 * c + 1])
15	    if u == 0:
16	        nc.wait_ge(s["t_a"], 9)
17	    if u >= 2:
18	        nc.wait_ge(s["m_h"], u - 1)
19	    for j in range(FT):
20	        ordered(k, M, a, j)
21	        if halfway and j == FT // 2:
22	            halfway()
23	        mm = nc.matmul(k.bank(u % 2), k.sb(f"q_hx{a}")[:, j, :], k.sb("q_wgu")[:, c, j, :], start=j == 0, stop=j == FT - 1)
24	    mm.then_inc(s["m_u"], 1)
25	def up_act(k, u):
26	    nc, s = k.nc.scalar, k.sem
27	    nc.wait_ge(s["m_u"], u + 1)
28	    if u >= 2:
29	        nc.wait_ge(s["m_h"], u - 1)
30	    nc.activation(k.sb("m_silu")[:, u % 2, :], k.bank(u % 2)[:, 0:CHUNK], ACT.Silu).then_inc(s["m_s"], 1)
31	def up_dve(k, u):
32	    nc, s = k.nc.vector, k.sem
33	    nc.wait_ge(s["m_s"], u + 1)
34	    if u >= 2:
35	        nc.wait_ge(s["m_t"], u - 1)
36	    nc.tensor_tensor(k.sb("m_tok")[:, u % 2, :], k.bank(u % 2)[:, CHUNK : 2 * CHUNK], k.sb("m_silu")[:, u % 2, :], MUL).then_inc(s["m_h"], 1)
~~~

M.sent is 32 for qwen and both empties wait for it, so mlp scatters cannot supply the 32; up_pe waits for t_a 9. Ring depth is 6. How does src/sections/second.py order sum_pe and the qwen MLP?

~~~text
$ cat -n src/sections/second.py | sed -n '1,80p'
1	from src.beit import tail as b_tail
2	from src.common import exchange, mlp, stream
3	from src.qwen import mlp as q_mlp
4	from src.qwen import oproj as q_oproj
5	from src.star import load as s_load
6	from src.star import mlp as s_mlp
7	from src.star import norm as s_norm
8	Q, S = q_mlp.M, s_mlp.M
9	def pe(k):
10	    q_mlp.up_pe(k, 0, lambda: q_oproj.sum_pe(k, 1))
11	    q_oproj.square_pe(k, 1)
12	    q_mlp.up_pe(k, 1)
13	    mlp.turn_pe(k, Q, 0)
14	    q_mlp.up_pe(k, 2)
15	    mlp.turn_pe(k, Q, 1)
16	    mlp.down_pe(k, Q, 0, lambda: mlp.turn_pe(k, Q, 2))
17	    q_mlp.up_pe(k, 3)
18	    q_mlp.up_pe(k, 4)
19	    mlp.turn_pe(k, Q, 3)
20	    s_norm.sum_pe(k, 0)
21	    q_mlp.up_pe(k, 5, lambda: s_norm.total_pe(k, 0))
22	    mlp.turn_pe(k, Q, 4)
23	    mlp.down_pe(k, Q, 1, lambda: mlp.turn_pe(k, Q, 5))
24	    s_mlp.up_pe(k, 0)
25	    s_mlp.up_pe(k, 1)
26	    s_norm.rows_pe(k, 0)
27	    mlp.turn_pe(k, S, 0)
28	    s_mlp.up_pe(k, 2, lambda: s_norm.sum_pe(k, 1))
29	    mlp.turn_pe(k, S, 1)
30	    s_norm.total_pe(k, 1)
31	    mlp.down_pe(k, S, 0, lambda: mlp.turn_pe(k, S, 2))
32	    s_norm.rows_pe(k, 1)
33	def act(k):
34	    q_oproj.rows_act(k, 1)
35	    k.warm("Silu", 3)
36	    for u in (0, 1, 2):
37	        q_mlp.up_act(k, u)
38	    mlp.down_act(k, Q, 0)
39	    q_mlp.up_act(k, 3)
40	    q_mlp.up_act(k, 4)
41	    s_norm.out_act(k, 0)
42	    s_norm.root_act(k, 0)
43	    k.warm("Silu", 6)
44	    q_mlp.up_act(k, 5)
45	    mlp.down_act(k, Q, 1)
46	    s_norm.rows_act(k, 0)
47	    k.warm("Gelu_apprx_tanh", 4)
48	    for u in (0, 1):
49	        s_mlp.up_act(k, u)
50	    s_norm.out_act(k, 1)
51	    s_mlp.up_act(k, 2)
52	    s_norm.root_act(k, 1)
53	    k.warm("Gelu_apprx_tanh", 5)
54	    mlp.down_act(k, S, 0)
55	    s_norm.rows_act(k, 1)
56	def dve(k):
57	    mlp.order_dve(k, Q, 0)
58	    q_oproj.rows_dve(k, 1)
59	    q_oproj.norm_dve(k, 1)
60	    q_mlp.up_dve(k, 0)
61	    q_mlp.up_dve(k, 1)
62	    mlp.turn_dve(k, Q, 0)
63	    q_mlp.up_dve(k, 2)
64	    mlp.turn_dve(k, Q, 1)
65	    mlp.turn_dve(k, Q, 2)
66	    mlp.down_dve(k, Q, 0)
67	    mlp.order_dve(k, Q, 1)
68	    q_mlp.up_dve(k, 3)
69	    q_mlp.up_dve(k, 4)
70	    mlp.turn_dve(k, Q, 3)
71	    s_norm.out_dve(k, 0)
72	    s_norm.moments_dve(k, 0)
73	    s_norm.norm_dve(k, 0)
74	    q_mlp.up_dve(k, 5)
75	    mlp.turn_dve(k, Q, 4)
76	    mlp.turn_dve(k, Q, 5)
77	    mlp.down_dve(k, Q, 1)
78	    mlp.order_dve(k, S, 0)
79	    s_norm.order_dve(k, 0)
80	    mlp.turn_dve(k, S, 0)
~~~

In src/sections/second.py sum_pe(1) runs inside the first qwen up step, and both qwen down empties precede the star order step on DVE. The question now is what the check reports for the changed kernel.

## Verdict

1. The change splits gathered tiles, moves qwen attention and q_opart to W1, reorders BEIT's MLP and delays tiles 3 and 4. 2. Counts: o_d still reaches 19 before ten residual adds, so RESIDUAL + 10 = 29 holds; t_p runs 1 to 5 up to late_pe, so rows wait a+6; t_a 9 still guards qwen up_pe. 3. Banks: down_pe(2) waits u_g 8 ahead of q_qkv.pe in banks 0 and 1; banks 6 and 7 pass by d_ed, d_ea, x_ed, x_ea; late_pe waits q_un 1 for bank 0. 4. Remote writes: q_recv_o covers b_h2T_all1 and b_recv[0], but peers need y_in1, sent after up_pe(1) and reduce_pe. q_h_all1 covers b_hidT0, read before d_in1. 5. q_hx lies on b_part, guarded by the new d_sent wait; q_part on b_recv follows late_pe on PE. 6. s_wup reaches W1+36,864, over b_wdown and q_opart; x_o 8 follows down_pe(4), and p_sent 32 cannot come from MLP scatters, since both empties wait for 32. 7. b_h2s0 and b_h2s1 lie on b_mixT and b_xown, read before o_p 8 and o_xb 2. 8. The engine orders show no cycle; the late tiles stand behind steps that do not need them. Open: credits in the unread part of the load files and the star norm, weighed as likely harmless.

Forecast: passes.

## The check

~~~text
tile_stack_beit_qwen317_starcoder3.py: 37 modules, 1754 lines
Relative error of output 0 in the simulator: 3.366e-03
Relative error of output 1 in the simulator: 4.791e-03
Relative error of output 2 in the simulator: 5.373e-03
1 passed
~~~

## What the pass rests on

The check passed with all outputs close to the reference. Banks 6 and 7 are shared by the late down steps and by qwen's output projection. Which wait on ACT's count stands before the last down_pe writes bank 7, and which banks do down_dve and down_act read?

~~~text
$ cat -n src/beit/mlp.py | sed -n '9,62p'
9	PAIR = (4, 6, 6, 6, 6)
10	def up_pe(k, g, after=lambda m: None):
11	    nc, s, (lo, hi) = k.nc.tensor, k.sem, GROUPS[g]
12	    if g == 0:
13	        clock.spin(k, 3, 10)
14	        stream.landed(k, nc, load.WUP)
15	    nc.wait_ge(s[f"h_in{g}"], exchange.LANDED)
16	    for m in range(MT):
17	        if g:
18	            nc.wait_ge(s["u_g"], m + 1)
19	        for j in range(FT):
20	            rhs = k.sb(f"b_h2T_all{g}")[:, :, j, :].rearrange("p r (a q) -> p a r q", q=16)
21	            mm = nc.matmul(k.bank(m)[:, 0 : (hi - lo) * 128], k.sb("b_wup")[:, j, m * 128 : (m + 1) * 128], rhs, start=j == 0, stop=j == FT - 1)
22	        mm.then_inc(s["u_m"], 1)
23	        after(m)
24	def up_act(k, g, m0=0, m1=MT):
25	    nc, s, (lo, hi) = k.nc.scalar, k.sem, GROUPS[g]
26	    for m in range(m0, m1):
27	        nc.wait_ge(s["u_m"], MT * g + m + 1)
28	        nc.activation(k.sb(f"b_hidT{g}")[:, m, :], k.bank(m)[:, 0 : (hi - lo) * 128], ACT.Gelu_apprx_tanh, bias=column(k, "beit_b_up", m)).then_inc(s["u_g"], 1)
29	def down_pe(k, a):
30	    nc, s = k.nc.tensor, k.sem
31	    g = int(a >= EARLY)
32	    t = a - GROUPS[g][0]
33	    if a == 0:
34	        stream.landed(k, nc, load.WDOWN)
35	        nc.wait_ge(s["o_d"], RESIDUAL + 2 * TILES)
36	    for n, (beit, qwen) in enumerate((("d_ed", "x_ed"), ("d_ea", "x_ea"))):
37	        if a >= EARLY:
38	            nc.wait_ge(s[beit], a)
39	        if a == TILES - 1:
40	            nc.wait_ge(s[qwen], 2)
41	        for m in range(MT):
42	            if n == 0 and t == 0:
43	                nc.wait_ge(s["u_g"], MT * g + m + 1)
44	            mm = nc.matmul(k.bank(PAIR[a] + n), k.sb(f"b_hidT{g}")[:, m, t * 128 : (t + 1) * 128], k.sb("b_wdown")[:, m, n * 512 : (n + 1) * 512], start=m == 0, stop=m == MT - 1)
45	        mm.then_inc(s["d_o"], 1)
46	def down_dve(k, a):
47	    nc, s = k.nc.vector, k.sem
48	    if a == 0:
49	        nc.wait_ge(s["a_sent"], exchange.SENT * TILES)
50	    nc.wait_ge(s["d_o"], 2 * a + 1)
51	    nc.tensor_copy(k.sb("b_part")[:, a, 0:512], k.bank(PAIR[a])).then_inc(s["d_ed"], 1)
52	def down_act(k, a):
53	    nc, s = k.nc.scalar, k.sem
54	    if a == 0:
55	        nc.wait_ge(s["a_sent"], exchange.SENT * TILES)
56	    nc.wait_ge(s["d_o"], 2 * a + 2)
57	    nc.activation(k.sb("b_part")[:, a, 512:1024], k.bank(PAIR[a] + 1), ACT.Copy).then_inc(s["d_ea"], 1)
58	def down_pool(k, a):
59	    k.nc.gpsimd.wait_ge(k.sem["d_ed"], a + 1)
60	    k.nc.gpsimd.wait_ge(k.sem["d_ea"], a + 1)
61	    exchange.scatter(k, k.sb("b_recv")[:, a, :], k.sb("b_part")[:, a, :], "R (S q) f -> S (R q) f", f"d_in{min(a, EARLY)}", "d_sent")
~~~

q_td 3 and q_rot 14 could order the same accesses another way. Does rotate_dve wait for any ACT step that comes after q_oproj.empty_act(0)?

~~~text
$ cat -n src/qwen/qkv.py | sed -n '14,72p'
14	        nc.tensor_copy(out, src).then_inc(k.sem["q_gd"], 1)
15	def pe(k, a, j0, j1):
16	    nc, s = k.nc.tensor, k.sem
17	    for j in range(j0, j1):
18	        if a == 0 and j == 0:
19	            for n in (load.WQ, load.WKV, load.WKV + 1):
20	                stream.landed(k, nc, n)
21	        if j % 4 == 0:
22	            nc.wait_ge(s["q_gd"], 4 * a + j // 4 + 1)
23	        mm = nc.matmul(k.bank(a), k.sb(f"q_hT{a}")[:, j, :], k.sb("q_wqkv")[:, j, :], start=j == 0, stop=j == FT - 1)
24	    if j1 == FT:
25	        mm.then_inc(s["q_qkv"], 1)
26	def root_act(k, a):
27	    nc, s, small = k.nc.scalar, k.sem, k.sb("q_small")
28	    nc.wait_ge(s[f"ss_in{a}"], exchange.LANDED)
29	    nc.activation(small[:, RS + a : RS + a + 1], k.sb("q_ss_all")[:, a : a + 1], ACT.Sqrt, bias=k.sb("eps6")[:], scale=1.0 / 1024).then_inc(s["root"], 1)
30	def root_dve(k, a):
31	    nc, s, rs = k.nc.vector, k.sem, k.sb("q_small")[:, RS + a : RS + a + 1]
32	    nc.wait_ge(s["root"], ROOT_QIN + a + 1)
33	    nc.reciprocal(rs, rs).then_inc(s["flip"], 1)
34	def empty_act(k, a):
35	    nc, s, small = k.nc.scalar, k.sem, k.sb("q_small")
36	    nc.wait_ge(s["flip"], ROOT_QIN + a + 1)
37	    nc.wait_ge(s["q_qkv"], a + 1)
38	    nc.activation(k.sb("q_un")[:, a, :], k.bank(a), ACT.Copy, scale=small[:, RS + a : RS + a + 1]).then_inc(s["q_un"], 1)
39	    nc.wait_ge(s["q_un"], a + 1)
40	    for h in range(3):
41	        nc.activation(k.sb("q_junk")[:, h, :], k.sb("q_un")[:, a, h * DH : (h + 1) * DH], ACT.Square,
42	                      accum_out=small[:, SSU + 3 * a + h : SSU + 3 * a + h + 1]).then_inc(s["q_sq"], 1)
43	    nc.wait_ge(s["q_sq"], 3 * a + 3)
44	    nc.activation(small[:, FR + 4 * a : FR + 4 * a + 3], small[:, SSU + 3 * a : SSU + 3 * a + 3], ACT.Sqrt, bias=k.sb("eps6")[:], scale=1.0 / DH).then_inc(s["root"], 1)
45	    k.warm("Exp", a)
46	def value_pool(k, a):
47	    nc, s = k.nc.gpsimd, k.sem
48	    nc.wait_ge(s["q_un"], a + 1)
49	    nc.tensor_copy(k.sb("q_v")[:, a, :], k.sb("q_un")[:, a, 3 * DH : 4 * DH]).then_inc(s["q_v"], 1)
50	def rotate_dve(k, a):
51	    nc, s, small = k.nc.vector, k.sem, k.sb("q_small")
52	    rope, tab, qk = k.sb("q_rope"), k.sb("q_tab"), k.sb("q_qk")
53	    nc.wait_ge(s["q_un"], a + 1)
54	    nc.wait_ge(*((s["q_rot"], 7) if a else (s["q_tab"], 8)))
55	    u = k.sb("q_un")[:, a, 0 : 3 * DH].rearrange("p (h two c) -> p two h c", two=2, c=DH // 2)
56	    for t, half in enumerate((0, 1, 1, 0)):
57	        nc.tensor_tensor(rope[:, t, :, :], u[:, half, :, :], tab[:, a, t, :, :], MUL).then_inc(s["q_rot"], 1)
58	    for n, op in enumerate((SUB, ADD)):
59	        nc.wait_ge(s["q_rot"], 7 * a + 2 * n + 2)
60	        nc.tensor_tensor(qk[:, a, :, n * 64 : n * 64 + 64], rope[:, 2 * n, :, :], rope[:, 2 * n + 1, :, :], op).then_inc(s["q_rot"], 1)
61	    fr = small[:, FR + 4 * a : FR + 4 * a + 3]
62	    nc.wait_ge(s["root"], ROOT_QK + a + 1)
63	    nc.reciprocal(fr, fr).then_inc(s["flip"], 1)
64	    nc.wait_ge(s["flip"], ROOT_QK + a + 1)
65	    nc.wait_ge(s["q_rot"], 7 * a + 6)
66	    nc.tensor_scalar(qk[:, a, 2, :], qk[:, a, 2, :], fr[:, 2:3], 0.0, MUL, ADD).then_inc(s["q_rot"], 1)
~~~

Which steps stand between q_oproj.pe(0, 2, 4) and down_pe(4) on PE, and where does ACT run q_oproj.empty_act(0)?

~~~text
$ cat -n src/sections/first.py | sed -n '24,84p'
24	    b_mlp.up_pe(k, 0)
25	    b_mlp.down_pe(k, 0)
26	    b_mlp.down_pe(k, 1)
27	    b_mlp.up_pe(k, 1, lambda m: m % 2 and b_tail.reduce_pe(k, m // 2))
28	    b_tail.square_pe(k, 0)
29	    b_tail.square_pe(k, 1)
30	    b_mlp.down_pe(k, 2)
31	    q_qkv.pe(k, 0, 0, 16)
32	    q_qkv.pe(k, 1, 0, 8)
33	    q_attn.turn_pe(k, 0)
34	    q_qkv.pe(k, 1, 8, 12)
35	    q_attn.scores_pe(k, 0)
36	    q_qkv.pe(k, 1, 12, 16)
37	    b_mlp.down_pe(k, 3)
38	    q_attn.weights_pe(k, 0)
39	    q_attn.mix_pe(k, 0)
40	    q_oproj.pe(k, 0, 0, 2)
41	    q_attn.turn_pe(k, 1)
42	    q_oproj.pe(k, 0, 2, 4)
43	    q_attn.scores_pe(k, 1)
44	    b_mlp.down_pe(k, 4)
45	    q_attn.weights_pe(k, 1)
46	    q_attn.mix_pe(k, 1)
47	    q_oproj.sum_pe(k, 0)
48	    q_oproj.pe(k, 1, 0, 2)
49	    q_oproj.square_pe(k, 0)
50	    q_oproj.pe(k, 1, 2, 4)
51	    b_tail.late_pe(k)
52	    for a in range(5):
53	        b_tail.rows_pe(k, a)
54	def act(k):
55	    b_load.gains(k, k.nc.scalar)
56	    consts.loads(k, k.nc.scalar, 0)
57	    b_ln1.act(k)
58	    b_attn.act(k)
59	    b_oproj.act(k)
60	    b_mlp.up_act(k, 0)
61	    b_mlp.down_act(k, 0)
62	    b_mlp.down_act(k, 1)
63	    b_mlp.up_act(k, 1, 0, 2)
64	    b_tail.square_act(k, 0)
65	    b_mlp.up_act(k, 1, 2, 4)
66	    b_tail.square_act(k, 1)
67	    b_tail.square_out(k, 0)
68	    b_tail.square_out(k, 1)
69	    k.warm("Sqrt", 5)
70	    b_mlp.down_act(k, 2)
71	    q_qkv.root_act(k, 0)
72	    q_qkv.root_act(k, 1)
73	    q_qkv.empty_act(k, 0)
74	    q_attn.soft_act(k, 0)
75	    b_mlp.down_act(k, 3)
76	    q_qkv.empty_act(k, 1)
77	    q_oproj.empty_act(k, 0)
78	    q_attn.soft_act(k, 1)
79	    b_mlp.down_act(k, 4)
80	    k.warm("Sqrt", 2)
81	    q_oproj.rows_act(k, 0)
82	    q_oproj.empty_act(k, 1)
83	    for a in range(5):
84	        b_tail.rows_act(k, a)
~~~

PE runs down_pe(4) right after q_oproj.pe(0, 2, 4) and scores_pe(1); on ACT the copy out of bank 7 stands after q_qkv.empty_act(1), so neither q_rot nor q_ex 2 covers it. Does the check report the second write to bank 7 when the wait for x_ea is taken away?

In down_pe, x_ea 2 holds the last tile's second half back from bank 7 until q_oproj.empty_act(0) has copied out c = 3. The other waits do not cover that copy: d_ea 4 counts down_act(3), q_ex 2 counts soft_act(0), both earlier on ACT, and q_td 3 comes from DVE, which waits for empty_act(1) of qkv, also earlier. With x_ed in its place, already met by the first half's wait, PE can restart bank 7 while ACT still reads it for q_opart, so the race detector should name these two accesses.

~~~diff
--- a/src/beit/mlp.py
+++ b/src/beit/mlp.py
@@ -33,7 +33,7 @@
     if a == 0:
         stream.landed(k, nc, load.WDOWN)
         nc.wait_ge(s["o_d"], RESIDUAL + 2 * TILES)
-    for n, (beit, qwen) in enumerate((("d_ed", "x_ed"), ("d_ea", "x_ea"))):
+    for n, (beit, qwen) in enumerate((("d_ed", "x_ed"), ("d_ea", "x_ed"))):
         if a >= EARLY:
             nc.wait_ge(s[beit], a)
         if a == TILES - 1:
~~~

The check should fail with a data race in PSUM bank 7: the PE matmul of down_pe(4), second half, against the ACT copy of q_oproj.empty_act(0) for c = 3.

~~~text
tile_stack_beit_qwen317_starcoder3.py: 37 modules, 1754 lines
E   concourse.bass_interp.WorkerRaceCondition: Worker process crashed during simulation: 1 (exit code 1), 2 (exit code 1), 3 (exit code 1), 4 (exit code 1), 5 (exit code 1), 6 (exit code 1), 7 (exit code 1), 8 (exit code 1)
E   Worker 1 raised bass_rust.PsumBankConflict: PSUM bank conflict (core 0): PE WRITE(psum_all) and the earlier Activation READ(psum_all) both use PSUM bank 7, partitions 0-31, and nothing orders them: the earlier instruction is Activation instruction #93 and engine PE is only synchronized with Activation instructions through #90. Two engines may not access one 2048-byte PSUM bank within the same 32-partition quadrant at the same time, reads included and whether or not their bytes overlap (here partitions 0-127 on Activation and 0-127 on PE): the bank is one single-ported RAM per partition and the hardware does not arbitrate. On trn2 the NEFF runs to completion and NRT reports TRAINIUM_NC_ERROR_TYPE_PSUM_COLLISION (NRT_EXEC_COMPLETED_WITH_ERR, code 1004), a colliding read can return corrupted data and a colliding Activation or DVE write is mostly dropped; measured for every pairing of a PE write, an Activation read or write and a DVE read or write in one block, clean across quadrants and across banks. Order the two with a semaphore wait, or put them on different banks. (neuron-cc's s
E   Prior Instruction I-2145 : ACT Activation wait:S[x_o]>=4 out=[dt.bfloat16@timed_kernel/q_opart_187_set+1536:[[4096, 128], [1, 512]]] in=[dt.float32@psum_all_set+3584:[[4096, 128], [1, 512]], 0, 1, 0] func=ActivationFunctionType.Copy  update:S[x_ea]++1 layer=timed_kernel
E   Current Instruction I-1410 :  PE Matmult wait:S[x_ed]>=2 out=[dt.float32@psum_all_set+3584:[[4096, 128], [1, 512]]] in=[dt.bfloat16@timed_kernel/b_wdown_114_set+512:[[4096, 128], [1, 512]], dt.bfloat16@timed_kernel/b_hidT1_138_set+256:[[1536, 128], [1, 128]]] start_tensor_calc=True stop_tensor_calc=False tile_size=(128, 128) tile_position=(0, 0)  layer=timed_kernel
E   Prior READ AP: PhysicalAccessPattern(ap=[[4096, 128], [1, 512]], offset=3584, dtype=dt.float32, dynamic_ap_info=None, memref='psum_all', memsetref='psum_all_set', shape_register=None, bass_ap=None)
E   Current WRITE AP: PhysicalAccessPattern(ap=[[4096, 128], [1, 512]], offset=3584, dtype=dt.float32, dynamic_ap_info=None, memref='psum_all', memsetref='psum_all_set', shape_register=None, bass_ap=None)
E   Prior Instruction Traceback:
E     File "test_sim_stack_beit_qwen317_starcoder3.py", line 1161, in test_tile_stack_beit_qwen317_starcoder3
E       _rtest()
E     File "test_sim_stack_beit_qwen317_starcoder3.py", line 867, in test_tile_stack_beit_qwen317_starcoder3
E       _ret = tile_stack_beit_qwen317_starcoder3_kernel(tc, ins, outs)
E     File "src/main.py:58, in tile_stack_beit_qwen317_starcoder3_kernel
E       sections_first__act(k)
E     File "src/sections/first.py:77, in sections_first__act
E       qwen_oproj__empty_act(k, 0)
E     File "src/qwen/oproj.py:32, in qwen_oproj__empty_act
E       k.nc.scalar.activation(k.sb("q_opart")[:, a, c * 512 : (c + 1) * 512], k.bank(4 + c), common_kit__ACT.Copy).then_inc(k.sem["x_ea"], 1)
E   Current Instruction Traceback:
E     File "test_sim_stack_beit_qwen317_starcoder3.py", line 1161, in test_tile_stack_beit_qwen317_starcoder3
E       _rtest()
E     File "test_sim_stack_beit_qwen317_starcoder3.py", line 867, in test_tile_stack_beit_qwen317_starcoder3
E       _ret = tile_stack_beit_qwen317_starcoder3_kernel(tc, ins, outs)
E     File "src/main.py:56, in tile_stack_beit_qwen317_starcoder3_kernel
E       sections_first__pe(k)
E     File "src/sections/first.py:44, in sections_first__pe
E       beit_mlp__down_pe(k, 4)
E     File "src/beit/mlp.py:44, in beit_mlp__down_pe
E       mm = nc.matmul(k.bank(beit_mlp__PAIR[a] + n), k.sb(f"b_hidT{g}")[:, m, t * 128 : (t + 1) * 128], k.sb("b_wdown")[:, m, n * 512 : (n + 1) * 512], start=m == 0, stop=m == beit_config__MT - 1)
E   (The other workers' errors are in this exception's `raised`, and on stderr.)
1 failed
~~~

## Why

In the changed src/beit/mlp.py, down_pe(4) writes banks 6 and 7 after q_oproj.pe(0, 2, 4) has filled them. Its second half waits for x_ea 2, which q_oproj.empty_act(0) supplies after copying bank 7 into q_opart. The changed kernel passed; with x_ed in place of x_ea, worker 1 raised PsumBankConflict within WorkerRaceCondition, naming that ACT read and the down_pe(4) matmul: PE was synchronized with ACT only through #90, the copy being #93. The runs isolate this wait alone; the moves to W1, the d_sent wait before q_hx0 and the s_wup credits were not tested separately. In these runs, PE's next write to bank 7 after q_oproj.pe(0, 2, 4) held with a wait for the count of ACT's copy of that content, and failed where DVE's count replaced it.

Read before the verdict: src/beit/plan.py:1-26, src/beit/oproj.py:1-80, src/common/mlp.py:1-80, src/qwen/attn.py:1-80, src/qwen/oproj.py:1-75, src/sections/first.py:76-150, src/qwen/mlp.py:1-60, src/sections/second.py:1-80.
